# Will this change to a Trainium2 kernel pass its check?

The kernel runs 3 model parts in a row (f5, fnetb, gmlpl) on the 8 cores of one Trainium2 chip. It is written with Tile and Bass and kept as a source tree under src/, which a build step joins into one file. The check builds it, runs it in the instruction-level simulator with the race detector on, and compares the outputs with a reference. The source before the change passes.

## The change

~~~diff
--- a/src/common/norms.py
+++ b/src/common/norms.py
@@ -20,20 +20,14 @@
         rstd(self.env, self.mv[:, 1:2], self.mv[:, 1:2], self.eps)
     def center(self, out, src):
         self.nc.vector.tensor_scalar(out, src, self.mv[:, 0:1], self.mv[:, 1:2], ALU.subtract, ALU.mult)
-    def spread(self, rows, packed):
-        n, width = 128 // self.G, packed.shape[1]
-        for g in (2, 0, 3, 1) if self.G == 4 else range(self.G):
-            copy = self.nc.vector.tensor_copy if g < self.G // 2 else self.nc.scalar.copy
-            copy(rows[:, width * g:width * g + width], packed[n * g:n * g + n, :])
-    def apply(self, src, gain, bias, tmp, out=None, rows=None):
+    def apply(self, src, gain, bias, tmp, out):
         self.nc.vector.scalar_tensor_tensor(tmp, src, self.mv[:, 0:1], gain, ALU.subtract, ALU.mult)
-        if out is not None:
-            self.nc.vector.scalar_tensor_tensor(out, tmp, self.mv[:, 1:2], bias, ALU.mult, ALU.add)
-            return
-        n, width = 128 // self.G, tmp.shape[1]
-        for g in range(self.G):
-            at = slice(n * g, n * g + n)
-            self.nc.vector.scalar_tensor_tensor(rows[:, width * g:width * g + width], tmp[at], self.mv[at, 1:2], bias[at], ALU.mult, ALU.add)
+        self.nc.vector.scalar_tensor_tensor(out, tmp, self.mv[:, 1:2], bias, ALU.mult, ALU.add)
+def spread(nc, rows, groups, pieces=None, act=(2,)):
+    n, w = 128 // groups, rows.shape[1] // groups
+    for g in pieces or range(1, groups):
+        copy = nc.scalar.copy if g in act else nc.vector.tensor_copy
+        copy(rows[0:n, w * g:w * g + w], rows[n * g:n * g + n, 0:w])
 def rstd(env, out, var, eps):
     env.nc.vector.tensor_scalar(out, var, eps, None, ALU.add)
     env.nc.gpsimd.tensor_tensor(out, out, env.consts.minus_half[0:out.shape[0], 0:out.shape[1]], ALU.pow)
--- a/src/common/packed.py
+++ b/src/common/packed.py
@@ -26,8 +26,8 @@
     return mm
 def two(first, second, n_k):
     return lambda k, col, width: (first if k < n_k else second)(k % n_k, col, width)
-def row_picks(ident, src, rows, lo, width):
-    return [(ident[0:src.shape[0], rows.start:rows.stop], src[:, lo:lo + width], 0, width)]
+def row_picks(ident, src, rows, lo, width, n=64):
+    return [(ident[0:n, rows.start:rows.stop], src[0:n, lo:lo + width], 0, width)]
 def picks(ident, src, n, w, rows, lo, width):
     out, at = [], lo
     while at < lo + width:
--- a/src/f5/attention.py
+++ b/src/f5/attention.py
@@ -5,14 +5,15 @@
 from src.f5 import config as C
 UNITS = [(h, g) for g in (1, 2, 0) for h in range(2)]
 BUSY = {4: 0, 5: 1, 6: 2}
-def cols(g, q):
-    return slice(256 * g + q, 256 * g + 256, 2)
+LAST_LATE = 3
+def cols(q):
+    return slice(q, 256, 2)
 class Attention:
     def __init__(self, env, q, k, v, values):
         self.env, self.nc, self.q, self.k, self.v, self.values = env, env.nc, q, k, v, values
         self.neg, self.rec = env.sb("neg_m", [128, 12]), env.sb("rec", [128, 2, 2, 1], F32)
         self.p = [env.sb(f"p{h}", [128, 6, C.T]) for h in range(2)]
-        self.out = {g.name: env.sb(f"mix_{g.name}", [128, g.slots, 128]) for g in (C.LATE, C.EARLY)}
+        self.out = {g: env.sb(f"mix{g}", [128, 2, 128]) for g in range(3)}
         self.s_ps = [env.ps(f"s_ps{i}", 2 * i, (128, 2, 512)) for i in range(2)]
         self.e_ps = [env.ps(f"e_ps{i}", 4 + i, (128, 2, 256)) for i in range(2)]
         self.m_ps, self.o_ps = env.ps("m_ps", 6, (1, 2, 128)), env.ps("o_ps", 7)
@@ -23,7 +24,7 @@
         (h, g), ps = UNITS[unit], self.s_ps[j]
         s.need("pe", self.free.get(f"s{j}"))
         for u in range(2):
-            mm = self.nc.tensor.matmul(ps[:, u, 0:384], self.q[h][:, cols(g, j)], self.k[h][:, 384 * u:384 * u + 384], start=True, stop=True)
+            mm = self.nc.tensor.matmul(ps[:, u, 0:384], self.q[h][g][:, cols(j)], self.k[h][:, 384 * u:384 * u + 384], start=True, stop=True)
         s.need("dve", s.mark("pe", mm))
         at = 2 * unit + j
         red = self.nc.vector.tensor_reduce(self.neg[:, at:at + 1], ps[:, :, 0:384], mybir.AxisListType.XY, ALU.max, negate=True)
@@ -34,7 +35,7 @@
         for j in range(2):
             mm = self.nc.tensor.matmul(self.m_ps[:, j, :], self.neg[:, 2 * unit + j:2 * unit + j + 1], self.env.consts.ident[:], start=True, stop=True)
         s.need("act", s.mark("pe", mm))
-        row = self.q[h][64:65, 256 * g:256 * g + 256].rearrange("a (p q) -> a q p", q=2)
+        row = self.q[h][g][64:65, :].rearrange("a (p q) -> a q p", q=2)
         self.free["m"] = self.rowed[unit] = s.mark("act", self.nc.scalar.copy(row, self.m_ps[:]))
     def weights(self, s, unit, tiles):
         h, g = UNITS[unit]
@@ -45,7 +46,7 @@
             s.need("pe", self.rowed[unit], self.free.get(f"e{b}"))
             for j in range(2):
                 r = slice(128 * (i + j), 128 * (i + j) + 128)
-                mm = self.nc.tensor.matmul(self.e_ps[b][:, j, :], self.k[h][:, r], self.q[h][:, tokens], start=True, stop=True)
+                mm = self.nc.tensor.matmul(self.e_ps[b][:, j, :], self.k[h][:, r], self.q[h][g][:], start=True, stop=True)
             s.need("act", s.mark("pe", mm))
             exp = self.nc.scalar.activation(self.p[h][:, i:i + 2, tokens], self.e_ps[b][:], ACT.Exp, scale=0.125)
             self.free[f"e{b}"] = self.weighed[unit] = s.mark("act", exp)
@@ -54,21 +55,24 @@
         s.need("pe", self.weighed[unit], self.valued, self.free.get("o"))
         for j in range(2):
             for i in range(6):
-                mm = self.nc.tensor.matmul(ps[:, j, h, :], self.p[h][:, i, cols(g, j)], self.v[:, i, h, :], start=i == 0, stop=i == 5)
+                mm = self.nc.tensor.matmul(ps[:, j, h, :], self.p[h][:, i, 256 * g:256 * g + 256][:, cols(j)], self.v[:, i, h, :], start=i == 0, stop=i == 5)
         self.multiplied[unit] = s.mark("pe", mm)
     def finish(self, s, unit, out):
         ps = self.o_ps[:, 0:260].rearrange("p (q h e) -> p q h e", q=2, h=2)
         s.need("dve", self.multiplied[unit])
         s.need("dve", s.mark("dve", self.nc.vector.reciprocal(self.rec[:], ps[:, :, :, 64:65])))
         rec = self.rec[:].to_broadcast([128, 2, 2, 64])
-        div = self.nc.vector.tensor_tensor(out.rearrange("p q (h e) -> p q h e", h=2), ps[:, :, :, 0:64], rec, ALU.mult)
+        div = self.nc.vector.tensor_tensor(out[:].rearrange("p q (h e) -> p q h e", h=2), ps[:, :, :, 0:64], rec, ALU.mult)
         self.free["o"] = s.mark("dve", div)
-        return self.free["o"]
-    def run(self, extras):
-        slots = {1: self.out["late"][:, 0:2], 2: self.out["late"][:, 2:4], 0: self.out["early"][:, 0:2]}
-        extras, used = extras
-        tiles = [*self.q, *self.k, self.v, self.neg, self.rec, *self.p, *self.e_ps, self.m_ps, self.o_ps,
-                 "ident", "zeros", *self.values.tiles(), *used]
+        s.ready(self.free["o"], out)
+    def close(self, s, unit):
+        self.product(s, unit)
+        h, g = UNITS[unit]
+        if h == 1:
+            self.finish(s, unit, self.out[g])
+    def run(self):
+        tiles = [*(t for head in self.q for t in head), *self.k, self.v, self.neg, self.rec, *self.p, *self.e_ps, self.m_ps, self.o_ps,
+                 "ident", "zeros", *self.values.tiles()]
         with Section(self.env, "attention", tiles) as s:
             for j in range(2):
                 self.maximum(s, 0, j)
@@ -86,6 +90,8 @@
                     self.free["o"] = self.valued = s.mark("act", take())
                 if unit < 4:
                     self.maximum(s, unit + 2, 0)
+                if unit == LAST_LATE + 1:
+                    self.close(s, LAST_LATE)
                 if unit < 5:
                     self.append(s, unit + 1)
                 if unit < 6:
@@ -94,18 +100,11 @@
                     self.maximum(s, unit + 2, 1)
                 else:
                     s.need("pe", self.free["s0"], self.free["s1"])
-                    if unit in extras:
-                        self.free["s0"] = extras[unit](s, self.s_ps[0])
                     mm = fill(self.env, BUSY[unit], self.s_ps[1][:, 0, :])
                 if unit == 6:
                     s.ready(s.mark("pe", mm), *self.s_ps)
                     s.ready(self.free["s0"], *self.s_ps)
-                if unit >= 1:
-                    self.product(s, unit - 1)
-                if unit >= 1 and UNITS[unit - 1][0] == 1:
-                    g = UNITS[unit - 1][1]
-                    token = self.finish(s, unit - 1, slots[g])
-                    if g != 1:
-                        s.ready(token, self.out["late" if g else "early"])
+                if unit >= 1 and unit - 1 != LAST_LATE:
+                    self.close(s, unit - 1)
         return self.out
 
--- a/src/f5/block.py
+++ b/src/f5/block.py
@@ -7,16 +7,13 @@
     x = env.sb(f"x_{group.name}", [128, group.W])
     env.stream.load(x, own_rows(x, env.ins["f5_x"], group.first, group.n_sets, env.pid, group.G))
     return x
-def turned_mix(env, group, got, banks):
-    nc = env.nc
-    mixT = env.sb(f"mixT_{group.name}", [128, 8, group.rows])
-    for g in range(group.n_sets):
-        ps = env.ps(f"got_ps{g}_{group.name}", banks[g], (128, 2, 128), BF)
-        for q in range(2):
-            landed = nc.tensor.transpose(ps[:, q, :], got[:, 2 * g + q, :], env.consts.ident[:])
-        out = mixT[:, :, 32 * g:32 * g + 32].rearrange("e r (p q) -> e q r p", q=2)
-        (nc.scalar.copy if g or group is C.EARLY else nc.vector.tensor_copy)(out, ps[:].rearrange("e q (r p) -> e q r p", r=8))
-    return mixT, landed
+def turn_mix(env, group, g, got, mixT, bank):
+    nc, ps = env.nc, env.ps(f"got_ps{g}_{group.name}", bank, (128, 2, 128), BF)
+    for q in range(2):
+        landed = nc.tensor.transpose(ps[:, q, :], got[:, q, :], env.consts.ident[:])
+    out = mixT[:, :, 32 * g:32 * g + 32].rearrange("e r (p q) -> e q r p", q=2)
+    (nc.scalar.copy if g or group is C.EARLY else nc.vector.tensor_copy)(out, ps[:].rearrange("e q (r p) -> e q r p", r=8))
+    return landed
 def modulated(nc, group, scale, shift):
     n, nb = group.rows, group.W // 128
     def take(engine, j, out, turned):
@@ -28,21 +25,25 @@
                 last = nc.vector.tensor_scalar(out[:, at], turned[:, at], scale[:, kt:kt + 1], shift[:, kt:kt + 1], ALU.mult, ALU.add)
         return last
     return take
-def run(env, group, got, x, gates, columns, w, banks, keep_warm, busy, meanwhile=lambda: None):
+def run(env, group, got, x, gates, columns, w, banks, before, busy, meanwhile):
     nc, n, W, name = env.nc, group.rows, group.W, group.name
-    ps = env.ps(f"o_ps_{name}", banks[2])
-    packed.bias_first(nc, ps, group.G, W, W, w["bo"])
-    mixT, landed = turned_mix(env, group, got, banks)
-    if group is C.LATE:
-        env.stream.hold(landed)
+    mixT = env.sb(f"mixT_{name}", [128, 8, n])
+    for g, mine in enumerate(got):
+        landed = turn_mix(env, group, g, mine, mixT, banks[g])
+        if mine is got[-1]:
+            ps = env.ps(f"o_ps_{name}", banks[2])
+            packed.bias_first(nc, ps, group.G, W, W, w["bo"])
+        if group is C.LATE and mine is got[-1]:
+            env.stream.hold(landed)
+        yield
     packed.rows_by_weight(nc, ps, group.G, W, W, lambda k: mixT[:, k, :], w["wo"], 8, opens=False)
     yield
     tmp, x1 = env.fp(f"tmp_{name}", [128, W]), env.fp(f"x1_{name}", [128, W])
     nc.vector.tensor_tensor(tmp[:], ps[:, 0:W], gates[0][:], ALU.mult)
     nc.vector.tensor_tensor(x1[:], tmp[:], x[:], ALU.add)
     yield
-    warm(env, 2 if group is C.LATE else 0)
-    norm = norms.Norm(env, f"ln_{name}", group.G, C.EPS, banks[0], keep_warm)
+    warm(env, before)
+    norm = norms.Norm(env, f"ln_{name}", group.G, C.EPS, banks[0])
     norm.measure(x1[:])
     meanwhile()
     norm.root()
@@ -58,18 +59,19 @@
     ps = core.down_ps
     yield
     nc.vector.tensor_tensor(tmp[:], ps[:, 0:W], gates[1][:], ALU.mult)
-    y = env.sb(f"y_{name}", [n, 1024])
-    for lo, hi in ((0, 512), (512, 768), (768, 1024)):
-        for g in range(lo // W, -(-hi // W)):
-            a, b = max(lo, W * g), min(hi, W * g + W)
-            at, c = slice(n * g, n * g + n), slice(a - W * g, b - W * g)
-            nc.vector.tensor_tensor(y[:, a:b], tmp[at, c], x1[at, c], ALU.add)
-        if lo == 512:
+    y = env.sb(f"y_{name}", [128, 1024])
+    nc.vector.tensor_tensor(y[:, 0:W], tmp[:], x1[:], ALU.add)
+    for lo, hi in ((W, 768), (768, 1024)):
+        while lo < hi:
+            g, c = divmod(lo, W)
+            size = min(W - c, hi - lo)
+            nc.vector.tensor_copy(y[0:n, lo:lo + size], y[n * g:n * g + n, c:c + size])
+            lo += size
+        if hi == 768:
             yield y
     return y
-def store(env, group, every, first, width):
-    for g in range(group.n_sets):
-        lo = 256 * (group.first + g)
-        rows = env.outs[0][lo:lo + 256, first:first + width].rearrange("(p q) c -> p q c", q=2)
-        env.nc.sync.dma_start(rows, every[:, 2 * g:2 * g + 2, 0:width])
+def store(env, sets, first, width):
+    for g, every in sets.items():
+        rows = env.outs[0][256 * g:256 * g + 256, first:first + width].rearrange("(p q) c -> p q c", q=2)
+        env.nc.sync.dma_start(rows, every)
 
--- a/src/f5/config.py
+++ b/src/f5/config.py
@@ -21,8 +21,8 @@
 WUP = Blocks("wup", 8, HID, 1, "f5_mod", "f5_early")
 WDOWN = Blocks("wdown", 16, D, 4, ["f5_front", "f5_sent", "f5_sent", "f5_sent"], "f5_early")
 WEIGHTS = [WO, WUP, WDOWN]
-BUFFERS = {"mod_rows": ([32, 512], F32), "mod_rest": ([32, 2, 512], F32), "got_late": ([128, 4, 128], BF), "got_early": ([128, 2, 128], BF),
-           "y_late_all": ([128, 4, 768], BF)}
+BUFFERS = {"mod_rows": ([32, 512], F32), "mod_rest": ([32, 2, 512], F32), **{f"got{g}": ([128, 2, 128], BF) for g in range(3)},
+           **{f"y{g}_all": ([128, 2, 768], BF) for g in (2, 1)}}
 REST_BUFFERS = {"y_early_all": ([128, 2, 1024], BF), "y_late_end": ([128, 4, 256], BF)}
 PLAN = [
     ("condr", 256, "start", "f5_front"), ("cond_t", 512, "start", "f5_front"), ("cond_s", 512, "start", "f5_front"),
@@ -37,20 +37,21 @@
     ("rope_f", 1536, "start", "f5_qkv"), ("cosT", 1536, "f5_mod", "f5_qkv"), ("sinT", 1536, "f5_mod", "f5_qkv"),
     ("rope_c0", 768, "f5_qkv", "f5_qkv"), ("rope_c1", 768, "f5_qkv", "f5_qkv"),
     ("rope_s0", 768, "f5_qkv", "f5_qkv"), ("rope_s1", 768, "f5_qkv", "f5_qkv"),
-    ("q_a0", 1536, "x1", "f5_att"), ("q_a1", 1536, "x1", "f5_att"),
+    *((f"q_a{_h}{_g}", 512, "x1", "f5_att") for _h in range(2) for _g in range(3)),
     ("k_a0", 1536, "x1", "f5_att"), ("k_a1", 1536, "x1", "f5_att"),
     ("v_a", 1568, "x1", "f5_att"), ("neg_m", 32, "f5_att", "f5_att"),
     ("p0", 9216, "f5_att", "f5_att"), ("p1", 9216, "f5_att", "f5_att"), ("rec", 64, "f5_att", "f5_att"),
-    ("y_late_all", 6144, "start", "fn1_mix"), ("y_late_end", 2048, "fn1_mix", "gm_in"), ("y_early_all", 4096, "fn1_mix", "gm_in"),
+    ("y1_all", 3072, "start", "fn1_mix"), ("y2_all", 3072, "start", "fn1_mix"), ("y_late_end", 2048, "fn1_mix", "gm_in"), ("y_early_all", 4096, "fn1_mix", "gm_in"),
 ]
 for _g, _b in ((LATE, "f5_ffn"), (EARLY, "f5_early")):
     _n, _w = _g.name, _g.W
     PLAN += [(f"gate_a_{_n}", 4 * _w, "f5_att", _b), (f"gate_f_{_n}", 4 * _w, "f5_att", _b), (f"x_{_n}", 2 * _w, "f5_mod" if _g is LATE else "start", _b),
-             (f"mix_{_n}", 256 * _g.slots, "f5_att", "f5_out"), (f"got_{_n}", 256 * _g.slots, "start", "f5_out"),
              (f"mixT_{_n}", 16 * _g.rows, "f5_out", "f5_out"), (f"tmp_{_n}", 4 * _w, "f5_out", _b),
              (f"x1_{_n}", 4 * _w, "f5_out", _b), (f"h_{_n}", 2 * _w, "f5_out", _b),
              (f"y_{_n}", 2048, "f5_ffn", "gm_in")]
     PLAN += norms.plan(f"ln_{_n}", _g.G, "f5_out", _b) + ffn.plan(_n, _w, 2 * _w, "f5_out", _b)
+for _g in range(3):
+    PLAN += [(f"mix{_g}", 512, "f5_att", "f5_out"), (f"got{_g}", 512, "start", "f5_out")]
 PLAN += [(f"x{_i}", 2048, "start" if _i < 2 else "x0", "f5_mod") for _i in range(6)]
 PLAN += [(f"wmod{_m}", 2048, "start" if _m < 2 else "x0", "f5_mod" if _m < 2 else "f5_qkv") for _m in range(6)]
 PLAN += [(f"w{_n}", 2048, "x0", "f5_qkv") for _n in "kqv"] + [(f"w{_n}_m", 2048, "f5_qkv", "f5_att") for _n in "kqv"]
--- a/src/f5/layer.py
+++ b/src/f5/layer.py
@@ -56,43 +56,49 @@
         env.enter(name)
     rest = modulation.Rest(env, sc, w["wmod"], w["bmod"])
     k1 = projection.begin(wk, 384, 768)
+    rest.take(env)
     projection.end(k0, ck, k)
     wq = qkv.scale(env, "q", g1, 8)
     cq = qkv.column(env, "q", w["bqkv"], m0, 1)
     q1 = projection.begin(wq, 256, 512)
     projection.end(k1, ck, k)
     wv = qkv.scale(env, "v", g1, 8)
-    values = qkv.Values(env, xT, v, wv, qkv.column(env, "v", w["bqkv"], m0, 1))
+    values = qkv.Values(env, xT, v, wv, qkv.column(env, "v", w["bqkv"], m0, 3))
     values.first(2)
     q2 = projection.begin(wq, 512, 768)
     projection.end(q1, cq, q)
-    rest.take(env)
+    rest = rest.send(env, ex)
     q0 = projection.begin(wq, 0, 256)
     projection.end(q2, cq, q)
     projection.end(q0, cq, q)
-    return Attention(env, *heads, values), rest.send(env, ex)
+    return Attention(env, *heads, values), rest
 def run(env, ex):
     w = env.w
     heads = qkv.open_heads(env)
     attention, rest = head(env, ex, heads)
     env.enter("f5_att")
     gmlpl_tables.mask(env, w["gm_pos"][0])
-    side = modulation.Late(env, rest, C.LATE)
-    mixed = attention.run(side.extras())
-    columns = (side.scale, side.shift, side.scale, side.shift)
-    got = {"late": ex.scatter("got_late", mixed["late"][:])}
+    mixed = attention.run()
+    got = {g: ex.scatter(f"got{g}", mixed[g][:]) for g in (1, 2)}
     env.stream.hold(ex.cc.last_trigger)
     env.enter("f5_sent")
-    got["early"] = ex.scatter("got_early", mixed["early"][:])
-    gates = {"late": [side.gate], "early": []}
+    got[0] = ex.scatter("got0", mixed[0][:])
+    side = modulation.Late(env, rest, 3)
+    columns, gates = (side.scale, side.shift, side.scale, side.shift), {"late": [], "early": []}
     def spread(group, which, name, bank):
         gates[group.name].append(modulation.spread(env, rest, group, which, name, bank))
-    late = block.run(env, C.LATE, got["late"], w["own_late"], gates["late"], columns, w, (0, 1, 2, 3, 3, 7), 2, 4,
-                     lambda: spread(C.LATE, 5, "gate_f", 5))
-    early = block.run(env, C.EARLY, got["early"], w["own_early"], gates["early"], columns, w, (4, 5, 6, 6, 6, 0), 4, 3)
+    late = block.run(env, C.LATE, [got[1], got[2]], w["own_late"], gates["late"], columns, w, (0, 1, 2, 3, 3, 7), 3, 4,
+                     lambda: (next(early), warm(env, 2)))
+    early = block.run(env, C.EARLY, [got[0]], w["own_early"], gates["early"], columns, w, (4, 5, 6, 6, 6, 0), 0, 3, lambda: warm(env, 6))
+    next(late)
+    warm(env, 1, 5)
+    next(late)
+    spread(C.LATE, 2, "gate_a", 4)
     next(late)
     env.enter("f5_out")
+    side.finish()
     next(early)
+    spread(C.LATE, 5, "gate_f", 5)
     next(late)
     next(late)
     env.enter("f5_norm")
@@ -103,7 +109,7 @@
     spread(C.EARLY, 5, "gate_f", 2)
     warm(env, 9, 1)
     y_late = next(late)
-    every = ex.gather_rows("y_late_all", y_late[:, 0:768], (0, 1))
+    every = {s: ex.gather_rows(f"y{1 + s}_all", y_late[32 * s:32 * s + 32, 0:768]) for s in (1, 0)}
     run_to_end(late)
     for _ in range(2):
         next(early)
@@ -112,14 +118,13 @@
         fnetb_tables.columns(env, sub, 1 + sub)
     fnetb_tables.affine(env, 0, "a", (4, 5))
     w["pos"] = gmlpl_tables.token_weights(env, *w["gm_pos"])
-    warm(env, 9, 3)
     return every, y_late, early
 def send_rest(ex, y_late, y_early):
-    ex.gather_rows("y_early_all", y_early[:], (0,))
+    ex.gather_rows("y_early_all", y_early[0:32, :])
     ex.gather_rows("y_late_end", y_late[:, 768:1024], (0, 1))
 def store_late(env, every):
-    block.store(env, C.LATE, every, 0, 768)
+    block.store(env, {1 + s: every[s][:] for s in (0, 1)}, 0, 768)
 def store_rest(env, ex):
-    block.store(env, C.LATE, ex["y_late_end"], 768, 256)
-    block.store(env, C.EARLY, ex["y_early_all"], 0, 1024)
+    block.store(env, {1 + s: ex["y_late_end"][:, 2 * s:2 * s + 2, :] for s in (0, 1)}, 768, 256)
+    block.store(env, {0: ex["y_early_all"][:]}, 0, 1024)
 
--- a/src/f5/modulation.py
+++ b/src/f5/modulation.py
@@ -82,22 +82,14 @@
     nc.vector.tensor_copy(m0[:].rearrange("p (h k) -> p h k", h=2), vector(both, 0))
     return g1, m0
 class Late:
-    def __init__(self, env, rest, group):
-        self.env, self.rest, self.group = env, rest, group
-        self.both, self.scale, self.shift = env.fp("mod_c2", [128, 4, 4]), env.fp("mod_scale", [128, 8]), env.fp("mod_shift", [128, 8])
-        self.gate = env.fp(f"gate_a_{group.name}", [128, group.W])
-    def extras(self):
-        return {4: self.spread, 5: self.columns}, [self.rest, self.both, self.scale, self.shift, self.gate, "eye", "sum4_b"]
-    def columns(self, s, ps):
-        nc = self.env.nc
-        mm, reduce = columns(self.env, ps[:, 1, 0:128].rearrange("p (k r) -> p k r", k=4), self.both, self.rest[:, 0, :])
-        s.need("dve", s.mark("pe", mm))
-        s.need("dve", s.mark("dve", reduce()))
-        s.mark("dve", nc.vector.tensor_scalar(self.scale[:].rearrange("p (h k) -> p h k", h=2), vector(self.both, 1), 1.0, None, ALU.add))
-        return s.mark("dve", nc.vector.tensor_copy(self.shift[:].rearrange("p (h k) -> p h k", h=2), vector(self.both, 0)))
-    def spread(self, s, ps):
-        s.need("dve", s.mark("pe", spread_matmuls(self.env, ps[:, 0, :], self.rest, self.group, 2)))
-        return s.mark("dve", self.env.nc.vector.tensor_copy(self.gate[:], ps[:, 0, 0:self.group.W]))
+    def __init__(self, env, rest, bank):
+        self.env, self.both = env, env.fp("mod_c2", [128, 4, 4])
+        self.scale, self.shift = env.fp("mod_scale", [128, 8]), env.fp("mod_shift", [128, 8])
+        self.reduce = columns(env, env.ps("mod_c2_ps", bank, (128, 4, 32))[:], self.both, rest[:, 0, :])[1]
+    def finish(self):
+        self.reduce()
+        self.env.nc.vector.tensor_scalar(self.scale[:].rearrange("p (h k) -> p h k", h=2), vector(self.both, 1), 1.0, None, ALU.add)
+        self.env.nc.vector.tensor_copy(self.shift[:].rearrange("p (h k) -> p h k", h=2), vector(self.both, 0))
 def spread_matmuls(env, ps, rest, group, which):
     n, w = group.rows, group.W
     for i, part in enumerate(pair(rest)):
--- a/src/f5/qkv.py
+++ b/src/f5/qkv.py
@@ -24,12 +24,12 @@
     nc.scalar.copy(col[:], ps[:])
     return col
 def open_heads(env):
-    q, k = [[env.sb(f"{name}_a{h}", [128, C.T]) for h in range(2)] for name in "qk"]
-    return q, k, env.sb("v_a", [128, 6, 2, 65])
+    q = [[env.sb(f"q_a{h}{g}", [128, 256]) for g in range(3)] for h in range(2)]
+    return q, [env.sb(f"k_a{h}", [128, C.T]) for h in range(2)], env.sb("v_a", [128, 6, 2, 65])
 def fill(env, heads):
     q, k, v = heads
     env.nc.vector.memset(v[:, :, :, 64:65], 1.0)
-    for tile in (*k, *q):
+    for tile in (*k, *(t for head in q for t in head)):
         env.nc.gpsimd.memset(tile[64:128, :], 0.0)
 def row_of_ones(env, k):
     for lo in (0, 384):
@@ -72,14 +72,15 @@
                 nc.tensor.matmul(ps[:, at - lo:at - lo + size], w[:, k, :], self.xT[u][:, k, first:first + size], start=k == 0, stop=k == 7)
             at += size
         return i, ps, lo, hi
-    def end(self, begun, col, heads):
+    def end(self, begun, col, out):
         i, ps, lo, hi = begun
-        nc, n, out = self.nc, hi - lo, self.env.ps(f"rot_ps{i}", (7, 1)[i])
+        nc, n, ps2 = self.nc, hi - lo, self.env.ps(f"rot_ps{i}", (7, 1)[i])
         parts = [self.env.sb(f"rope_{name}{i}", [128, 384]) for name in "cs"]
         for part, table in zip(parts, self.tables):
             nc.vector.scalar_tensor_tensor(part[:, 0:n], ps[:, 0:n], col[:], table[:, lo:hi], ALU.add, ALU.mult)
-        nc.tensor.matmul(out[:, 0:n], self.env.consts.ident[:], parts[0][:, 0:n], start=True, stop=False)
-        nc.tensor.matmul(out[:, 0:n], self.rope[:, 0:128], parts[1][:, 0:n], start=False, stop=True)
+        nc.tensor.matmul(ps2[:, 0:n], self.env.consts.ident[:], parts[0][:, 0:n], start=True, stop=False)
+        nc.tensor.matmul(ps2[:, 0:n], self.rope[:, 0:128], parts[1][:, 0:n], start=False, stop=True)
         for h in range(2):
-            nc.scalar.copy(heads[h][0:64, lo:hi], out[64 * h:64 * h + 64, 0:n])
+            rows = out[h][lo // 256][0:64, :] if isinstance(out[h], list) else out[h][0:64, lo:hi]
+            nc.scalar.copy(rows, ps2[64 * h:64 * h + 64, 0:n])
 
--- a/src/fnetb/config.py
+++ b/src/fnetb/config.py
@@ -19,7 +19,7 @@
 FIRST_BUFFERS |= {f"m0_got{g}q{q}": ([128, D], BF) for g in (1, 0) for q in range(2)}
 LAST_BUFFERS |= {f"m1_got{g}q{q}": ([128, D], BF) for g in (1, 0) for q in range(2)}
 PLAN = [
-    ("ct_rows", 1024, "f5_mod", "f5_ffn"), ("st_rows", 1024, "f5_mod", "f5_ffn"), ("ct", 1024, "f5_out", "fn1_mix"), ("landed", 32, "fn0_mix", "fn1_mix"),
+    ("ct_rows", 1024, "f5_mod", "f5_ffn"), ("st_rows", 1024, "f5_mod", "f5_ffn"), ("ct", 1024, "f5_out", "fn1_mix"), ("landed", 32, "fn0_mix", "gm_mix"),
     ("bup_c0", 32, "f5_ffn", "f5_early"), ("bup_c1", 32, "f5_ffn", "gm_mix"),
     ("x_next", 1536, "fn0_ffn", "fn1_mix"),
 ]
@@ -34,7 +34,7 @@
                  (f"{_t}_hidT", 1536, _a, _b), *((f"{_t}_part{_q}", 1536, _a, _b) for _q in range(2)), (f"{_t}_tmp", 768, _a, _b)]
         PLAN += norms.plan(f"ln_b{_s}{_g}", 4, _a, _b)
 for _g in range(2):
-    PLAN += [(f"x1_all{_g}", 3072, "start", "fn1_mix"), (f"fn0{_g}_out", 384, "fn0_ffn", "f5_early"), (f"fn1{_g}_out", 384, "fn1_ffn", "end"), (f"y1_rows{_g}", 1536, "fn1_ffn", "end"), (f"y1_all{_g}", 3072, "fn1_mix", "end")]
+    PLAN += [(f"x1_all{_g}", 3072, "start", "fn1_mix"), (f"fn0{_g}_rows", 1536, "fn0_ffn", "f5_early"), (f"fn1{_g}_rows", 1536, "fn1_ffn", "end"), (f"y1_all{_g}", 3072, "fn1_mix", "end")]
 for _w in WEIGHTS:
     PLAN += _w.plan()
 
--- a/src/fnetb/ffn.py
+++ b/src/fnetb/ffn.py
@@ -18,17 +18,19 @@
     norm = norms.Norm(env, f"ln_b{sub}{g}", 4, C.EPS, banks[1], keep_warm, before)
     norm.measure(ps[:, 0:W])
     norm.root()
-    tmp, out = env.fp(f"{tag}_tmp", [128, W]), env.sb(f"{tag}_out", [128, W]) if sub else None
-    rows = None if sub else env.x_next[32 * g:32 * g + 32, :]
-    norm.apply(ps[:, 0:W], w[f"gb{sub}"][:], w[f"bb{sub}"][:], tmp[:], out and out[:], rows)
+    rows = env.sb(f"{tag}_rows", [128, C.D])
+    norm.apply(ps[:, 0:W], w[f"gb{sub}"][:], w[f"bb{sub}"][:], env.fp(f"{tag}_tmp", [128, W])[:], rows[:, 0:W])
     if sub == 0:
-        yield ex.gather_rows(f"x1_all{g}", rows)
+        norms.spread(nc, rows, 4)
+        every = ex.gather_rows(f"x1_all{g}", rows[0:32, :])
+        nc.scalar.copy(env.x_next[32 * g:32 * g + 32, :], rows[0:32, :])
+        yield every
     else:
-        yield out
-        result = env.sb(f"y1_rows{g}", [32, C.D])
-        for c in range(4):
-            nc.scalar.copy(result[:, W * c:W * c + W], out[32 * c:32 * c + 32, :])
-        ex.gather_rows(f"y1_all{g}", result[:])
+        yield rows
+        norms.spread(nc, rows, 4, (1, 2), (1, 2))
+        yield
+        norms.spread(nc, rows, 4, (3,), (3,))
+        ex.gather_rows(f"y1_all{g}", rows[0:32, :])
 def store(env, ex, g):
     (env.nc.sync if g else env.nc.scalar).dma_start(env.outs[1][256 * g:256 * g + 256, :].rearrange("(p q) c -> p q c", q=2), ex[f"y1_all{g}"][:])
 
--- a/src/fnetb/layer.py
+++ b/src/fnetb/layer.py
@@ -8,16 +8,17 @@
     *C.WUP[0].entries("fnetb_w_m0up"), *C.WDOWN[0].entries("fnetb_w_m0down"),
     *C.WUP[1].entries("fnetb_w_m1up"), *C.WDOWN[1].entries("fnetb_w_m1down"),
 ]
+def landed(env, values):
+    return env.nc.scalar.copy(env.sb("landed", [1, 8])[:], values)
 def resume(env, tiles, stage):
-    landed = env.sb("landed", [1, 8])
-    env.stream.hold(env.nc.scalar.copy(landed[:], tiles[-1][0:1, 0, 0:8]))
+    env.stream.hold(landed(env, tiles[-1][0:1, 0, 0:8]))
     env.enter(stage)
-def first(env, ex, every, tiles, own, meanwhile):
+def first(env, ex, every, tiles, own, begun, meanwhile):
     resume(env, tiles, "fn0_mix")
-    x1 = mixing.run(env, 0, every, tiles, own)
+    x1 = mixing.run(env, 0, every, tiles, own, begun)
     env.enter("fn0_ffn")
     env.x_next = env.sb("x_next", [64, C.D])
-    one, two = ffn.run(env, ex, 0, 1, x1, (0, 1, 2, 3, 4), keep_warm=11, before=2), ffn.run(env, ex, 0, 0, x1, (5, 6, 0, 1, 5), keep_warm=4, before=2)
+    one, two = ffn.run(env, ex, 0, 1, x1, (0, 1, 2, 3, 4), keep_warm=7, before=2), ffn.run(env, ex, 0, 0, x1, (5, 6, 0, 1, 5), keep_warm=4, before=2)
     next(one)
     next(two)
     meanwhile[0]()
--- a/src/fnetb/mixing.py
+++ b/src/fnetb/mixing.py
@@ -41,7 +41,8 @@
     norm = norms.Norm(env, f"ln_a{sub}", 2, C.EPS, 3, 6, 2)
     norm.measure(ps[:, 0:C.W])
     norm.root()
-    x1 = env.sb(f"m_rows{sub}", [64, C.D])
-    norm.apply(ps[:, 0:C.W], w[f"ga{sub}"][:], w[f"ba{sub}"][:], env.fp(f"fn_tmp{sub}", [128, C.W])[:], rows=x1)
+    x1 = env.sb(f"m_rows{sub}", [128, C.D])
+    norm.apply(ps[:, 0:C.W], w[f"ga{sub}"][:], w[f"ba{sub}"][:], env.fp(f"fn_tmp{sub}", [128, C.W])[:], x1[:, 0:C.W])
+    norms.spread(env.nc, x1, C.G)
     return x1
 
--- a/src/gmlpl/config.py
+++ b/src/gmlpl/config.py
@@ -14,7 +14,7 @@
     ("wpos", 1024, "f5_mod", "gm_mix"), ("wposT", 1024, "f5_ffn", "gm_out"), ("bpos", 512, "f5_mod", "gm_mix"),
     ("gm_gain", 32, "fn0_ffn", "gm_in"), ("gm_bias", 32, "fn0_ffn", "gm_in"), ("side_b", 1536, "fn1_ffn", "gm_in"),
     ("gate_b", 32, "fn1_ffn", "gm_mix"), ("wside_m", 4608, "f5_early", "gm_in"), ("wgate_m", 4608, "fn1_ffn", "gm_in"), ("g_s", 768, "fn1_ffn", "gm_mix"),
-    ("b_s", 768, "fn1_ffn", "gm_mix"), ("h_rows", 1536, "fn1_ffn", "gm_in"), ("h_hat", 384, "fn1_ffn", "gm_in"),
+    ("b_s", 768, "fn1_ffn", "gm_mix"), ("h_rows", 1536, "fn1_ffn", "gm_in"),
     ("h_all", 3072, "fn1_mix", "gm_in"), ("gm_xT", 3072, "gm_in", "gm_in"), ("side", 1536, "gm_in", "gm_mix"),
     ("side_st", 64, "gm_in", "gm_mix"), ("side_row", 512, "gm_in", "gm_mix"), ("side_got", 512, "fn1_mix", "gm_mix"),
     ("side_ev", 384, "gm_in", "gm_mix"), ("side_mv", 32, "gm_in", "gm_mix"), ("side_rs", 32, "gm_in", "gm_mix"), ("side_tmp", 1536, "gm_mix", "gm_mix"),
--- a/src/gmlpl/enter.py
+++ b/src/gmlpl/enter.py
@@ -16,9 +16,8 @@
     norm = norms.Norm(env, "ln_in", 4, C.EPS, 1, 4)
     norm.measure(ps[:, 0:256])
     norm.root()
-    h = env.sb("h_rows", [32, C.INPUT])
-    hat = env.sb("h_hat", [128, 192])
-    norm.center(hat[:], y1[:])
-    norm.spread(h, hat)
-    return ex.gather_rows("h_all", h[:])
+    h = env.sb("h_rows", [128, C.INPUT])
+    norm.center(h[:, 0:192], y1[:, 0:192])
+    norms.spread(env.nc, h, 4)
+    return ex.gather_rows("h_all", h[0:32, :])
 
--- a/src/gmlpl/layer.py
+++ b/src/gmlpl/layer.py
@@ -12,7 +12,7 @@
     every = enter.run(env, ex, y1)
     yield
     env.enter("gm_in")
-    b = split.Split(env, "gm", 6, (0, 1, 2, 3))
+    b = split.Split(env, "gm", 6, (0, 1, 2, 3, 4))
     side, row = spatial.side_columns(env, b, every, folded.w["side"], folded.rows)
     got = ex.gather("side_got", row[:], "R s t -> S (R s) t")
     yield
--- a/src/gmlpl/spatial.py
+++ b/src/gmlpl/spatial.py
@@ -7,13 +7,13 @@
     nc, k = env.nc, env.consts
     side, st = env.sb("side", [128, 2, C.MINE]), env.fp("side_st", [128, 2, 6])
     row = env.fp("side_row", [12, 128])
-    b.open_banks()
+    b.open_banks(5)
     with Section(env, "side", [b.xT, every, side, st, wside, bside, "ident", "ones", "eye", "zeros"]) as s:
-        tokens, taken = b.turn(s, every), []
         banks = [b.bank(s) for q in range(2)]
         for ps, i in banks:
             for part in range(2):
                 packed.full(nc, ps[:, 0:C.MINE], k.ones[0:1, 0:128], bside[:, part, :], part == 0, False)
+        tokens, taken = b.turn(s, every), []
         for q, (ps, i) in enumerate(banks):
             for j in range(6):
                 if j % 2 == 0:
--- a/src/schedule.py
+++ b/src/schedule.py
@@ -27,8 +27,11 @@
                 env.enter("x0")
                 every, late, early = f5.run(env, ex)
                 fillers = (lambda: (next(early), fnetb_tables.affine(env, 0, "b", (2, 3)),
-                                    fnetb_tables.affine(env, 1, "a", (2, 3)), warm(env, 8)), lambda: env.enter("f5_early"))
-                x = fnetb.first(env, ex, lambda s: every[:, s, :], [every], late, fillers)
+                                    fnetb_tables.affine(env, 1, "a", (2, 3)), warm(env, 2)), lambda: env.enter("f5_early"))
+                slot = lambda s: every[s // 2][:, s % 2, :]
+                begun = mixing.begin(env, 0, slot, every[1])
+                warm(env, 2, 3)
+                x = fnetb.first(env, ex, slot, [every[1], every[0]], late, begun, fillers)
                 early = run_to_end(early)
                 env.w["folded"] = gmlpl_tables.Folded(env, 1)
                 env.w["folded"].fold("side", env.w["gm_side"][0])
@@ -57,14 +60,17 @@
     gm = gmlpl.run(env, ex, y1)
     next(gm)
     next(cold)
-    warm(env, 13, 4)
+    warm(env, 3, 4)
     f5.send_rest(ex, late, early)
     next(gm)
-    next(hot, None)
+    next(hot)
     next(cold)
     next(gm)
+    next(cold)
+    f5.store_rest(env, ex)
+    fnetb.landed(env, ex["side_got"][0:1, 0:8])
+    next(hot, None)
     next(cold, None)
-    f5.store_rest(env, ex)
     next(gm)
     for g in (1, 0):
         fnetb.store_set(env, ex, g)
~~~

## Review

The diff replaces the got and mix buffers and moves rest.take, send, the Late columns and the norm rows to other places, and its hunks in src/f5/config.py edit BUFFERS and PLAN. Which start and end stages does the unchanged part of src/f5/config.py give to the tiles that the change uses earlier or later?

~~~text
$ cat -n src/f5/config.py | sed -n '1,75p'
1	from src.common import ffn, norms
2	from src.common.cores import EIGHT
3	from src.common.env import BF, F32
4	from src.common.stream import Blocks
5	T, D, HID, HEADS, DH = 768, 1024, 2048, 2, 64
6	EPS = 1e-6
7	SHARDS = {
8	    "f5_cond": (None, EIGHT), "f5_w_mod": (EIGHT, None),
9	    "f5_w_q": (None, EIGHT), "f5_w_k": (None, EIGHT), "f5_w_v": (None, EIGHT),
10	    "f5_b_q": (EIGHT,), "f5_b_k": (EIGHT,), "f5_b_v": (EIGHT,),
11	}
12	class Group:
13	    def __init__(self, name, first, n_sets):
14	        self.name, self.first, self.n_sets = name, first, n_sets
15	        self.slots = 2 * n_sets
16	        self.rows = 32 * n_sets
17	        self.G = 128 // self.rows
18	        self.W = D // self.G
19	LATE, EARLY = Group("late", 1, 2), Group("early", 0, 1)
20	WO = Blocks("wo", 8, D, 4, "f5_mod", "f5_out")
21	WUP = Blocks("wup", 8, HID, 1, "f5_mod", "f5_early")
22	WDOWN = Blocks("wdown", 16, D, 4, ["f5_front", "f5_sent", "f5_sent", "f5_sent"], "f5_early")
23	WEIGHTS = [WO, WUP, WDOWN]
24	BUFFERS = {"mod_rows": ([32, 512], F32), "mod_rest": ([32, 2, 512], F32), "got_late": ([128, 4, 128], BF), "got_early": ([128, 2, 128], BF),
25	           "y_late_all": ([128, 4, 768], BF)}
26	REST_BUFFERS = {"y_early_all": ([128, 2, 1024], BF), "y_late_end": ([128, 4, 256], BF)}
27	PLAN = [
28	    ("condr", 256, "start", "f5_front"), ("cond_t", 512, "start", "f5_front"), ("cond_s", 512, "start", "f5_front"),
29	    ("cond_c", 32, "start", "f5_qkv"), ("bmod", 2048, "start", "f5_qkv"), ("mod_mine", 2048, "start", "f5_front"),
30	    ("mod_mine_b", 4096, "f5_mod", "f5_qkv"), ("vT0", 768, "f5_qkv", "f5_att"), ("vT1", 768, "f5_qkv", "f5_att"), ("mod_rows", 2048, "start", "f5_qkv"), ("mod_rest", 4096, "start", "f5_ffn"),
31	    ("mod_c", 64, "f5_mod", "f5_qkv"), ("mod1", 32, "f5_mod", "f5_qkv"), ("mod0", 32, "f5_mod", "f5_qkv"),
32	    ("mod_c2", 64, "f5_att", "f5_att"), ("mod_scale", 32, "f5_att", "f5_early"), ("mod_shift", 32, "f5_att", "f5_early"),
33	    ("x_st0", 64, "start", "f5_qkv"), ("x_st1", 64, "start", "f5_qkv"), ("x_mv0", 32, "start", "f5_qkv"), ("x_mv1", 32, "start", "f5_qkv"),
34	    ("xhat0", 2048, "x0", "f5_mod"), ("xhat1", 2048, "x0", "f5_mod"), ("xT0", 6144, "x0", "f5_att"), ("xT1", 6144, "x0", "f5_att"),
35	    ("bqkv", 768, "start", "f5_qkv"), ("c_q", 32, "f5_mod", "f5_qkv"), ("c_k", 32, "f5_mod", "f5_qkv"), ("c_v", 32, "f5_mod", "f5_att"),
36	    ("cs", 768, "start", "f5_qkv"), ("csT", 1536, "f5_mod", "f5_qkv"), ("rope", 768, "f5_mod", "f5_qkv"),
37	    ("rope_f", 1536, "start", "f5_qkv"), ("cosT", 1536, "f5_mod", "f5_qkv"), ("sinT", 1536, "f5_mod", "f5_qkv"),
38	    ("rope_c0", 768, "f5_qkv", "f5_qkv"), ("rope_c1", 768, "f5_qkv", "f5_qkv"),
39	    ("rope_s0", 768, "f5_qkv", "f5_qkv"), ("rope_s1", 768, "f5_qkv", "f5_qkv"),
40	    ("q_a0", 1536, "x1", "f5_att"), ("q_a1", 1536, "x1", "f5_att"),
41	    ("k_a0", 1536, "x1", "f5_att"), ("k_a1", 1536, "x1", "f5_att"),
42	    ("v_a", 1568, "x1", "f5_att"), ("neg_m", 32, "f5_att", "f5_att"),
43	    ("p0", 9216, "f5_att", "f5_att"), ("p1", 9216, "f5_att", "f5_att"), ("rec", 64, "f5_att", "f5_att"),
44	    ("y_late_all", 6144, "start", "fn1_mix"), ("y_late_end", 2048, "fn1_mix", "gm_in"), ("y_early_all", 4096, "fn1_mix", "gm_in"),
45	]
46	for _g, _b in ((LATE, "f5_ffn"), (EARLY, "f5_early")):
47	    _n, _w = _g.name, _g.W
48	    PLAN += [(f"gate_a_{_n}", 4 * _w, "f5_att", _b), (f"gate_f_{_n}", 4 * _w, "f5_att", _b), (f"x_{_n}", 2 * _w, "f5_mod" if _g is LATE else "start", _b),
49	             (f"mix_{_n}", 256 * _g.slots, "f5_att", "f5_out"), (f"got_{_n}", 256 * _g.slots, "start", "f5_out"),
50	             (f"mixT_{_n}", 16 * _g.rows, "f5_out", "f5_out"), (f"tmp_{_n}", 4 * _w, "f5_out", _b),
51	             (f"x1_{_n}", 4 * _w, "f5_out", _b), (f"h_{_n}", 2 * _w, "f5_out", _b),
52	             (f"y_{_n}", 2048, "f5_ffn", "gm_in")]
53	    PLAN += norms.plan(f"ln_{_n}", _g.G, "f5_out", _b) + ffn.plan(_n, _w, 2 * _w, "f5_out", _b)
54	PLAN += [(f"x{_i}", 2048, "start" if _i < 2 else "x0", "f5_mod") for _i in range(6)]
55	PLAN += [(f"wmod{_m}", 2048, "start" if _m < 2 else "x0", "f5_mod" if _m < 2 else "f5_qkv") for _m in range(6)]
56	PLAN += [(f"w{_n}", 2048, "x0", "f5_qkv") for _n in "kqv"] + [(f"w{_n}_m", 2048, "f5_qkv", "f5_att") for _n in "kqv"]
57	for _w in WEIGHTS:
58	    PLAN += _w.plan()
~~~

The lines show mod_c2 planned from f5_att to f5_att at line 32, while the diff builds Late after env.enter("f5_sent") and calls side.finish after f5_out. Following enter and fp from the diff: where are stages defined and tiles placed?

~~~text
$ grep -rnE 'def (enter|fp|sb|ps|place|retire|warm|fill|gather|gather_rows|scatter|begin|open_banks|bank|hold|landed|finish|turn|ready|need)\b|STAGES|"f5_sent"|"f5_norm"|BUFFERS|mixing\.begin|open_banks' src
src/gmlpl/config.py:12:BUFFERS = {"h_all": ([128, 2, INPUT], BF), "side_got": ([96, 128], F32), **{f"gm_gotq{q}": ([128, D], BF) for q in range(2)}, **{f"y2_all{h}": ([128, 2, D // 2], BF) for h in range(2)}}
src/gmlpl/layer.py:20:    b.open_banks(3)
src/gmlpl/leave.py:8:    b.open_banks()
src/gmlpl/leave.py:12:def finish(env, ex, got, bout, y1):
src/gmlpl/spatial.py:10:    b.open_banks()
src/schedule.py:11:STAGES = ["start", "x0", "x1", "f5_mod", "f5_front", "f5_qkv", "f5_att", "f5_sent", "f5_out", "f5_norm", "f5_ffn",
src/schedule.py:17:        env = Env(tc, ins, outs, Arena(sbuf, psum, plan, STAGES, LIMIT))
src/schedule.py:25:            with round_of(env, {**f5_config.BUFFERS, **fnetb_config.FIRST_BUFFERS}) as ex:
src/schedule.py:35:                begun = mixing.begin(env, 1, x[0], x[1][0])
src/schedule.py:37:            with round_of(env, {**f5_config.REST_BUFFERS, **fnetb_config.LAST_BUFFERS, **gmlpl_config.BUFFERS}) as ex:
src/common/warm.py:2:def warm(env, n, bank=BANK):
src/common/warm.py:5:def fill(env, n, ps):
src/common/section.py:40:    def need(self, engine, *tokens):
src/common/section.py:51:    def ready(self, token, *tiles):
src/common/arena.py:53:    def bank(self, name, first, shape=(128, 512), dtype=mybir.dt.float32):
src/common/split.py:9:    def open_banks(self, n=4):
src/common/split.py:12:    def bank(self, s):
src/common/split.py:18:    def turn(self, s, every):
src/common/split.py:62:    b.open_banks()
src/common/split.py:66:    b.open_banks()
src/common/split.py:75:    b.open_banks()
src/common/stream.py:34:    def hold(self, ins):
src/common/consts.py:60:    def finish(self, env, full):
src/common/env.py:10:    def enter(self, stage):
src/common/env.py:14:    def sb(self, name, shape, dtype=BF):
src/common/env.py:16:    def fp(self, name, shape):
src/common/env.py:18:    def ps(self, name, bank, shape=(128, 512), dtype=F32):
src/common/ffn.py:16:    def open_banks(self, up=True, down=True):
src/common/ffn.py:22:    def turn(self, s, src, blocks, out, tokens, take=None):
src/common/ffn.py:69:        self.open_banks()
src/common/ffn.py:77:        self.open_banks(down=False)
src/common/ffn.py:81:        self.open_banks(up=False)
src/common/exchange.py:15:    def gather(self, name, in_, pattern, **sizes):
src/common/exchange.py:17:    def gather_rows(self, name, rows, sets=(0,)):
src/common/exchange.py:21:    def scatter(self, name, in_):
src/fnetb/mixing.py:6:def begin(env, sub, every, tile):
src/fnetb/config.py:17:FIRST_BUFFERS = {f"{name}{g}": GATHERED for g in (1, 0) for name in ("m0_all", "x1_all")}
src/fnetb/config.py:18:LAST_BUFFERS = {f"{name}{g}": GATHERED for g in (1, 0) for name in ("m1_all", "y1_all")}
src/fnetb/config.py:19:FIRST_BUFFERS |= {f"m0_got{g}q{q}": ([128, D], BF) for g in (1, 0) for q in range(2)}
src/fnetb/config.py:20:LAST_BUFFERS |= {f"m1_got{g}q{q}": ([128, D], BF) for g in (1, 0) for q in range(2)}
(51 lines in all)
~~~

The grep showed the stage list at src/schedule.py line 11, with f5_sent and f5_out right after f5_att, the use of Arena at line 17, and a function bank in src/common/arena.py. Taken from that hit: how does Arena place a planned tile, and what happens when a tile is opened or used outside its planned stages?

~~~text
$ cat -n src/common/arena.py | sed -n '1,75p'
1	import random
2	from concourse import mybir
3	ALIGN = 32
4	BANK = 2048
5	SEEDS = 60
6	def haste(placed, at, size, a, b):
7	    cost = 0
8	    for lo, hi, x, y in placed:
9	        if lo < at + size and at < hi:
10	            gap = a - y if y < a else x - b
11	            cost += {1: 8, 2: 3, 3: 1}.get(gap, 0)
12	    return cost
13	def fit(plan, stages, order, limit):
14	    placed, out, total = [], {}, 0
15	    for i in order:
16	        name, size, first, last = plan[i]
17	        a, b = stages.index(first), stages.index(last)
18	        size, at = -(-size // ALIGN) * ALIGN, 0
19	        for lo, hi, x, y in sorted(placed):
20	            if x <= b and a <= y and lo < at + size and at < hi:
21	                at = hi
22	        if at + size > limit:
23	            return None
24	        total += haste(placed, at, size, a, b)
25	        placed.append((at, at + size, a, b))
26	        out[name] = at
27	    return total, out
28	def solve(plan, stages, limit):
29	    assert len({e[0] for e in plan}) == len(plan), "two entries share a name"
30	    assert all(stages.index(a) <= stages.index(b) for _, _, a, b in plan), "an entry ends before it starts"
31	    fits = []
32	    for seed in range(SEEDS):
33	        rnd = random.Random(seed)
34	        weight = [e[1] * (1 + (0.5 * rnd.random() if seed else 0)) for e in plan]
35	        fits.append(fit(plan, stages, sorted(range(len(plan)), key=lambda i: -weight[i]), limit))
36	    fits = [f for f in fits if f]
37	    assert fits, f"no fit within {limit}; bytes per stage: {peaks(plan, stages)}"
38	    return min(fits, key=lambda f: f[0])[1]
39	def peaks(plan, stages):
40	    return {s: sum(size for _, size, a, b in plan if stages.index(a) <= i <= stages.index(b)) for i, s in enumerate(stages)}
41	class Arena:
42	    def __init__(self, sbuf, psum, plan, stages, limit):
43	        self.sbuf, self.psum = sbuf, psum
44	        self.offsets = solve(plan, stages, limit)
45	        self.sizes = {name: size for name, size, _, _ in plan}
46	    def tile(self, name, shape, dtype):
47	        words = 1
48	        for n in shape[1:]:
49	            words *= n
50	        size = words * mybir.dt.size(dtype)
51	        assert size <= self.sizes[name], f"{name}: {size} bytes, {self.sizes[name]} planned"
52	        return self.sbuf.tile(shape, dtype, name=name, offset=self.offsets[name])
53	    def bank(self, name, first, shape=(128, 512), dtype=mybir.dt.float32):
54	        return self.psum.tile(list(shape), dtype, name=name, offset=first * BANK)
~~~

fit keeps tiles on separate bytes where their planned stages overlap (lines 13 to 27), and tile (lines 46 to 52) checks size but no stage, so mod_c2, opened after f5_sent and reduced after f5_out, may lie on tiles planned from there. Open hazards: those bytes, the split got and y queues, PSUM banks, SBUF shifts. Which entries name f5_att, f5_sent or f5_out?

~~~text
$ grep -rnE '"(f5_sent|f5_out|f5_att)"|STAGES|def plan|env\.enter\(' src
src/gmlpl/layer.py:14:    env.enter("gm_in")
src/gmlpl/layer.py:25:    env.enter("gm_mix")
src/schedule.py:11:STAGES = ["start", "x0", "x1", "f5_mod", "f5_front", "f5_qkv", "f5_att", "f5_sent", "f5_out", "f5_norm", "f5_ffn",
src/schedule.py:17:        env = Env(tc, ins, outs, Arena(sbuf, psum, plan, STAGES, LIMIT))
src/schedule.py:26:                env.consts = consts.Consts(env, lambda: env.enter("start"))
src/schedule.py:27:                env.enter("x0")
src/schedule.py:30:                                    fnetb_tables.affine(env, 1, "a", (2, 3)), warm(env, 8)), lambda: env.enter("f5_early"))
src/schedule.py:42:    env.enter("fn1_ffn")
src/common/stream.py:56:    def plan(self):
src/common/ffn.py:85:def plan(tag, width, hidden, first, last):
src/common/norms.py:40:def plan(tag, groups, first, last):
src/fnetb/config.py:11:COS_D = Blocks("cd", 6, D, 3, "f5_out", "fn1_mix")
src/fnetb/config.py:12:SIN_D = Blocks("sd", 6, D, 3, "f5_out", "fn1_mix")
src/fnetb/config.py:22:    ("ct_rows", 1024, "f5_mod", "f5_ffn"), ("st_rows", 1024, "f5_mod", "f5_ffn"), ("ct", 1024, "f5_out", "fn1_mix"), ("landed", 32, "fn0_mix", "fn1_mix"),
src/fnetb/layer.py:14:    env.enter(stage)
src/fnetb/layer.py:18:    env.enter("fn0_ffn")
src/f5/config.py:20:WO = Blocks("wo", 8, D, 4, "f5_mod", "f5_out")
src/f5/config.py:22:WDOWN = Blocks("wdown", 16, D, 4, ["f5_front", "f5_sent", "f5_sent", "f5_sent"], "f5_early")
src/f5/config.py:30:    ("mod_mine_b", 4096, "f5_mod", "f5_qkv"), ("vT0", 768, "f5_qkv", "f5_att"), ("vT1", 768, "f5_qkv", "f5_att"), ("mod_rows", 2048, "start", "f5_qkv"), ("mod_rest", 4096, "start", "f5_ffn"),
src/f5/config.py:32:    ("mod_c2", 64, "f5_att", "f5_att"), ("mod_scale", 32, "f5_att", "f5_early"), ("mod_shift", 32, "f5_att", "f5_early"),
src/f5/config.py:34:    ("xhat0", 2048, "x0", "f5_mod"), ("xhat1", 2048, "x0", "f5_mod"), ("xT0", 6144, "x0", "f5_att"), ("xT1", 6144, "x0", "f5_att"),
src/f5/config.py:35:    ("bqkv", 768, "start", "f5_qkv"), ("c_q", 32, "f5_mod", "f5_qkv"), ("c_k", 32, "f5_mod", "f5_qkv"), ("c_v", 32, "f5_mod", "f5_att"),
src/f5/config.py:40:    ("q_a0", 1536, "x1", "f5_att"), ("q_a1", 1536, "x1", "f5_att"),
src/f5/config.py:41:    ("k_a0", 1536, "x1", "f5_att"), ("k_a1", 1536, "x1", "f5_att"),
src/f5/config.py:42:    ("v_a", 1568, "x1", "f5_att"), ("neg_m", 32, "f5_att", "f5_att"),
src/f5/config.py:43:    ("p0", 9216, "f5_att", "f5_att"), ("p1", 9216, "f5_att", "f5_att"), ("rec", 64, "f5_att", "f5_att"),
src/f5/config.py:48:    PLAN += [(f"gate_a_{_n}", 4 * _w, "f5_att", _b), (f"gate_f_{_n}", 4 * _w, "f5_att", _b), (f"x_{_n}", 2 * _w, "f5_mod" if _g is LATE else "start", _b),
src/f5/config.py:49:             (f"mix_{_n}", 256 * _g.slots, "f5_att", "f5_out"), (f"got_{_n}", 256 * _g.slots, "start", "f5_out"),
src/f5/config.py:50:             (f"mixT_{_n}", 16 * _g.rows, "f5_out", "f5_out"), (f"tmp_{_n}", 4 * _w, "f5_out", _b),
src/f5/config.py:51:             (f"x1_{_n}", 4 * _w, "f5_out", _b), (f"h_{_n}", 2 * _w, "f5_out", _b),
src/f5/config.py:53:    PLAN += norms.plan(f"ln_{_n}", _g.G, "f5_out", _b) + ffn.plan(_n, _w, 2 * _w, "f5_out", _b)
src/f5/config.py:56:PLAN += [(f"w{_n}", 2048, "x0", "f5_qkv") for _n in "kqv"] + [(f"w{_n}_m", 2048, "f5_qkv", "f5_att") for _n in "kqv"]
src/f5/layer.py:36:        env.enter(name)
src/f5/layer.py:56:        env.enter(name)
src/f5/layer.py:78:    env.enter("f5_att")
src/f5/layer.py:85:    env.enter("f5_sent")
src/f5/layer.py:94:    env.enter("f5_out")
src/f5/layer.py:98:    env.enter("f5_norm")
src/f5/layer.py:101:    env.enter("f5_ffn")
~~~

Entries starting at f5_sent or f5_out include three wdown blocks, cd and sd (src/fnetb/config.py lines 11 and 12), mixT, tmp, x1, h, ln and ffn tiles; those may lie on mod_c2. Blocks and hold come from src/common/stream.py: when does the stream open and fill a block after enter?

~~~text
$ cat -n src/common/stream.py | sed -n '1,80p'
1	from concourse import mybir
2	from src.common.env import F32
3	RING = 14
4	RUN = 1024
5	SHORT = 256
6	BIAS_ROWS = {
7	    "bout": ("bias", 0, 0, 1024),
8	    "bo": ("bias", 0, 1024, 1024), "bup": ("bias", 32, 0, 2048),
9	    "bdown": ("bias", 32, 2048, 1024), "bup0": ("bias", 0, 2048, 384), "bup1": ("bias", 0, 2432, 384),
10	    "bdown0": ("bias", 64, 0, 768), "bdown1": ("bias", 64, 768, 768),
11	    "bside": ("bias_gm", 0, 0, 384), "bgate": ("bias_gm", 0, 384, 384),
12	    **{f"{kind}{sub}": ("norms", 32 * sub, 768 * i, 768) for sub in range(2) for i, kind in enumerate(("ga", "ba", "gb", "bb"))},
13	    "g_in": ("norms", 64, 0, 1024), "b_in": ("norms", 64, 1024, 1024), "g_s": ("norms", 64, 2048, 384), "b_s": ("norms", 64, 2432, 384),
14	}
15	BIAS_BYTES = {"bias": 6144, "bias_gm": 1536, "norms": 6144}
16	class Stream:
17	    def __init__(self, env):
18	        self.env = env
19	        self.sems = [env.tc.alloc_semaphore(f"stream{i}") for i in range(RING)]
20	        self.n, self.gate = 0, None
21	    def load(self, tile, pieces, engine=None, run=None):
22	        if engine is self.env.nc.gpsimd:
23	            for dst, src in pieces:
24	                engine.dma_start(dst, src)
25	            return
26	        sem, gate, self.gate = self.sems[self.n % RING], self.gate, None
27	        self.n += 1
28	        with self.env.tc.tile_critical(name=f"load{self.n}", done={(sem, 16 * len(pieces)): [tile[:]]}) as section:
29	            if gate is not None:
30	                info = mybir.DependencyInfo(mybir.DependencyClass.Sync, mybir.DependencyReason.DATA)
31	                self.env.tc.add_manual_dep(section, gate.ins.name, info, reason="the exchange has the DMA engines first")
32	            for dst, src in pieces:
33	                (engine or self.env.nc.sync).dma_start(dst, src, max_dma_last_dim=run).then_inc(sem, 16)
34	    def hold(self, ins):
35	        self.gate = ins
36	    def row(self, name, src):
37	        tile_name, line, at, width = BIAS_ROWS[name]
38	        tile = self.env.bias[tile_name]
39	        view = tile[line:line + 1, at:at + width]
40	        engine = self.env.nc.gpsimd if tile_name == "norms" else self.env.nc.sync
41	        engine.dma_start(view, src.rearrange("(a n) -> a n", a=1))
42	        return Row(tile, view, self.env.consts.ones[line:line + 1, :])
43	class Row:
44	    def __init__(self, tile, view, ones):
45	        self.tile, self.view, self._ones = tile, view, ones
46	    def __call__(self, col, width):
47	        return self.view[:, col:col + width]
48	    def ones(self, n):
49	        return self._ones[:, 0:n]
50	class Blocks:
51	    def __init__(self, name, n_k, width, step, first, last):
52	        self.name, self.n_k, self.width, self.step, self.last = name, n_k, width, step, last
53	        n = n_k // step
54	        self.first = [first] * n if isinstance(first, str) else first
55	        self.tiles = [None] * n
56	    def plan(self):
57	        return [(f"{self.name}.{i}", 2 * self.step * self.width, first, self.last) for i, first in enumerate(self.first)]
58	    def entries(self, key, engine=None):
59	        stages = list(dict.fromkeys(self.first))
60	        return [(stage, self.name, lambda env, stage=stage: self.load(env, env.ins[key], stage, engine)) for stage in stages]
61	    def some(self, key, tiles):
62	        return self.first[tiles[0]], self.name, lambda env: self.load(env, env.ins[key], tiles=tiles)
63	    def load(self, env, src, stage=None, engine=None, tiles=None):
64	        for i, first in enumerate(self.first):
65	            if i in tiles if tiles else stage in (None, first):
66	                lo, tile = 128 * self.step * i, env.sb(f"{self.name}.{i}", [128, self.step, self.width])
67	                rows = src[lo:lo + 128 * self.step, :].rearrange("(k p) n -> p k n", p=128)
68	                run = None
69	                if self.step == 1 and self.width > RUN:
70	                    tile_view, rows = tile[:, 0, :], rows[:, 0, :]
71	                    run = max(r for r in (512, 768, 1024) if self.width % r == 0)
72	                env.stream.load(tile, [(tile[:] if run is None else tile_view, rows)], engine and getattr(env.nc, engine), run)
73	                self.tiles[i] = tile
74	        return self
75	    def __call__(self, k, col, width):
76	        return self.tiles[k // self.step][:, k % self.step, col:col + width]
77	def spread_row(env, name, row, groups, bank):
78	    width = row.view.shape[1] // groups
79	    t, ps, n = env.sb(name, [128, width]), env.ps(f"{name}_ps", bank), 128 // groups
80	    for g in range(groups):
~~~

Blocks.load opens each block with env.sb when enter runs (lines 63 to 73), and Stream.load gates the next load that is not on gpsimd on the held instruction (lines 22 to 31). So cd and sd open at enter("f5_out"), before side.finish. Following the offset argument of Arena.tile into lib: what does opening a tile over another live tile do?

~~~text
$ grep -rnE '(offset: |offset=|overlap|evict|released tile|after release|stale|def release|deadlock|Deadlock|cycle)' lib/concourse
(library or docs, not printed)
~~~

The lib hits listed deadlock names in tile_scheduler_rust.pyi (lines 6, 110, 141) and release_reaches_alloc in tile_pool_deps_rust.pyi (line 15), but did not show what opening a tile over another does. In the pages on Tile: how does a pool with given offsets treat an older tile on the same bytes?

~~~text
$ grep -rnE '(same bytes|takes? (the|its) (place|bytes|slot)|offset=|at an offset|released|earlier tile|older tile|old tile|is dead|overlapping tile|tiles? that overlap|waits? for (the|its) release)' docs
(library or docs, not printed)
~~~

The grep pointed to docs/trainium-docs/programming-models/02-tile.md, lines 48 to 65, on hand-placed tiles: the first write of such a tile waits for the last use of tiles written before it on the shared bytes, and a deadlock message is described. Which rule covers the first write of a newer tile on an older tile's bytes?

~~~text
$ cat -n docs/trainium-docs/programming-models/02-tile.md | sed -n '46,68p'
(library or docs, not printed)
~~~

For tiles placed with offset=, docs line 48 has a tile's first write held back until earlier-written tiles on its bytes are used for the last time; line 62 has the compile refuse one instruction that reads a tile and writes another on shared bytes. mod_c2's first write comes after the enter("f5_out") loads. From COS_D, SIN_D, y1 and row_picks in printed lines: who loads and uses them?

~~~text
$ grep -rnE 'COS_D|SIN_D|WDOWN\b|wdown|row_picks|[^_.]y1\b|mod_c2|def columns|mixing\.(begin|run)|"ct"|LIMIT' src
src/gmlpl/layer.py:9:def run(env, ex, y1):
src/gmlpl/layer.py:12:    every = enter.run(env, ex, y1)
src/gmlpl/layer.py:29:    leave.finish(env, ex, got, w["gm_out"][1], y1)
src/gmlpl/leave.py:12:def finish(env, ex, got, bout, y1):
src/gmlpl/leave.py:14:    split.fold(env, lambda g: banks[g % 2], got, C.D, bout, residual(env, y1))
src/gmlpl/enter.py:6:def residual(env, y1):
src/gmlpl/enter.py:7:    return lambda g: packed.picks(env.consts.ident, y1, 32, 192, range(32), column(g), 256)
src/gmlpl/enter.py:8:def run(env, ex, y1):
src/gmlpl/enter.py:10:    terms = [residual(env, y1)(g) for g in range(4)]
src/gmlpl/enter.py:21:    norm.center(hat[:], y1[:])
src/schedule.py:13:LIMIT = 212800
src/schedule.py:17:        env = Env(tc, ins, outs, Arena(sbuf, psum, plan, STAGES, LIMIT))
src/schedule.py:35:                begun = mixing.begin(env, 1, x[0], x[1][0])
src/schedule.py:40:                tail(env, ex, mixing.run(env, 1, *x, begun), late, early)
src/schedule.py:56:    y1 = next(hot)
src/schedule.py:57:    gm = gmlpl.run(env, ex, y1)
src/common/split.py:59:def block_in_steps(env, tag, every, wup, bup, wdown, width, banks):
src/common/split.py:67:    with Section(env, f"{tag}_1", [b.xT, hidT, wup, bup, wdown]) as s:
src/common/split.py:68:        b.partial(s, parts, hidT, wdown, width, b.inner(s, hidT, wup, 6, bup, [], range(2, 3)))
src/common/split.py:72:def block(env, tag, every, wup, bup, wdown, width, banks):
src/common/split.py:76:    with Section(env, tag, [b.xT, hidT, every, wup, bup, wdown, "ident"]) as s:
src/common/split.py:78:        b.partial(s, parts, hidT, wdown, width, b.inner(s, hidT, wup, 6, bup, tokens))
src/common/packed.py:29:def row_picks(ident, src, rows, lo, width):
src/common/ffn.py:62:    def downs(self, s, gelu, outs, wdown, bdown, n_k, extra=None):
src/common/ffn.py:66:        mm = packed.rows_by_weight(self.nc, self.down_ps, self.G, self.W, self.W, pick(self.hidT, self.G, self.H // 128), wdown, n_k, extra=extra, opens=False)
src/common/ffn.py:68:    def run(self, x, wup, bup, n_up, wdown, bdown, n_down, extra=None, take=None, uses=(), warm=0, busy=0):
src/common/ffn.py:70:        tiles = [self.xT, self.hid, self.hidT, *self.t_ps, *self.up_ps, self.down_ps, x, bup, wdown, bdown, "ident", *uses]
src/common/ffn.py:74:            self.downs(s, gelu, outs, wdown, bdown, n_down, extra)
src/common/ffn.py:75:    def run_in_two(self, x, wup, bup, n_up, wdown, bdown, n_down, take, uses, busy=0):
src/common/ffn.py:83:        with Section(self.env, self.tag + "_down", [self.hid, self.hidT, *self.t_ps, self.down_ps, wdown, bdown, "ident"]) as s:
src/common/ffn.py:84:            self.downs(s, None, [], wdown, bdown, n_down)
src/fnetb/mixing.py:7:    ps, ct = [env.ps(f"u_ps{sub}{i}", i, (128, 3, 128)) for i in range(2)], env.w["ct"]
src/fnetb/mixing.py:20:    with Section(env, f"mixing{sub}", [uT, *ps, out, w["ct"], w["cd"], w["sd"], own, *(tiles[1:] if begun else tiles), "ident"]) as s:
src/fnetb/mixing.py:26:                    angles = w["ct"][:, slot].rearrange("p h i -> p (h i)")
src/fnetb/mixing.py:32:        residual = lambda g: packed.row_picks(ident, own, range(64), C.W * g, C.W)
src/fnetb/config.py:11:COS_D = Blocks("cd", 6, D, 3, "f5_out", "fn1_mix")
src/fnetb/config.py:12:SIN_D = Blocks("sd", 6, D, 3, "f5_out", "fn1_mix")
src/fnetb/config.py:14:WDOWN = [Blocks(f"wdown{s}", 3, D, 3, ("fn0_mix", "fn1_mix")[s], ("f5_early", "gm_mix")[s]) for s in range(2)]
src/fnetb/config.py:15:WEIGHTS = [COS_D, SIN_D, *WUP, *WDOWN]
src/fnetb/config.py:22:    ("ct_rows", 1024, "f5_mod", "f5_ffn"), ("st_rows", 1024, "f5_mod", "f5_ffn"), ("ct", 1024, "f5_out", "fn1_mix"), ("landed", 32, "fn0_mix", "fn1_mix"),
(57 lines in all)
~~~

The grep showed mixing's Section at src/fnetb/mixing.py line 20 uses cd and sd, while y1 is read through packed.picks (src/gmlpl/enter.py line 7), whose body stays unread, and directly by norm.center (line 21). From mixing.begin in the diff and that Section: where are cd and sd last used, what does begin open before fn0_mix, and do the slots match the dictionary?

~~~text
$ cat -n src/fnetb/mixing.py | sed -n '1,50p'
1	from src.common import norms, packed
2	from src.common.section import Section
3	from src.common.warm import warm
4	from src.fnetb import config as C
5	HALVES = ((0, 1, 2, 6, 7, 8), (3, 4, 5, 9, 10, 11))
6	def begin(env, sub, every, tile):
7	    ps, ct = [env.ps(f"u_ps{sub}{i}", i, (128, 3, 128)) for i in range(2)], env.w["ct"]
8	    with Section(env, f"mixing{sub}_1", [*ps, ct, tile]) as s:
9	        for half in range(2):
10	            for j in range(3):
11	                f = 128 * (3 * half + j)
12	                for slot in (2, 3):
13	                    mm = env.nc.tensor.matmul(ps[half][:, j, :], every(slot)[:, f:f + 128], ct[:, slot].rearrange("p h i -> p (h i)"), start=j == 0 and slot == 2, stop=False)
14	        s.mark("pe", mm)
15	    return ps
16	def products(env, sub, every, tiles, own, begun=None):
17	    nc, w, ident = env.nc, env.w, env.consts.ident
18	    uT, ps = env.sb(f"uT{sub}", [128, 6, 128]), begun or [env.ps(f"u_ps{sub}{i}", i, (128, 3, 128)) for i in range(2)]
19	    out, ready = env.ps(f"y_ps{sub}", 2), []
20	    with Section(env, f"mixing{sub}", [uT, *ps, out, w["ct"], w["cd"], w["sd"], own, *(tiles[1:] if begun else tiles), "ident"]) as s:
21	        for half in range(2):
22	            for j in range(3):
23	                f = 128 * (3 * half + j)
24	                slots = (0, 1) if begun else (2, 3, 0, 1)
25	                for slot in slots:
26	                    angles = w["ct"][:, slot].rearrange("p h i -> p (h i)")
27	                    mm = nc.tensor.matmul(ps[half][:, j, :], every(slot)[:, f:f + 128], angles, start=slot == 2, stop=slot == 1 and (j == 2 or not begun))
28	            engine, copy = (("act", nc.scalar.copy), ("dve", nc.vector.tensor_copy))[half]
29	            s.need(engine, s.mark("pe", mm))
30	            ready.append(s.mark(engine, copy(uT[:, 3 * half:3 * half + 3, :], ps[half][:])))
31	        lhs = lambda k: uT[:, k % 6, 64 * (k // 6):64 * (k // 6) + 64]
32	        residual = lambda g: packed.row_picks(ident, own, range(64), C.W * g, C.W)
33	        for half, ks in enumerate(HALVES):
34	            s.need("pe", ready[half])
35	            mm = packed.rows_by_weight(nc, out, C.G, C.W, C.W, lhs, packed.two(w["cd"], w["sd"], 6), 12, ks=ks,
36	                                       extra=residual if half else None, opens=not half, closes=bool(half))
37	        s.mark("pe", mm)
38	    return out
39	def run(env, sub, every, tiles, own, begun=None):
40	    ps, w = products(env, sub, every, tiles, own, begun), env.w
41	    norm = norms.Norm(env, f"ln_a{sub}", 2, C.EPS, 3, 6, 2)
42	    norm.measure(ps[:, 0:C.W])
43	    norm.root()
44	    x1 = env.sb(f"m_rows{sub}", [64, C.D])
45	    norm.apply(ps[:, 0:C.W], w[f"ga{sub}"][:], w[f"ba{sub}"][:], env.fp(f"fn_tmp{sub}", [128, C.W])[:], rows=x1)
46	    return x1
~~~

Lines 20 to 37 show cd and sd used by the mixing product after the gathered late rows; begin (lines 6 to 15) reads slots 2 and 3, which are every[1], and allocates PSUM banks 0 and 1. From env.enter and env.fp in the diff: does enter load the stage's blocks at once, and does the pool tile open at the planned offset unchecked?

~~~text
$ cat -n src/common/env.py | sed -n '1,40p'
1	from concourse import mybir
2	BF, F32 = mybir.dt.bfloat16, mybir.dt.float32
3	ACT, ALU = mybir.ActivationFunctionType, mybir.AluOpType
4	class Env:
5	    def __init__(self, tc, ins, outs, arena):
6	        self.tc, self.nc, self.ins, self.outs, self.arena = tc, tc.nc, ins, outs, arena
7	        self.pid = tc.nc.sync.partition_id()
8	        self.consts = self.stream = None
9	        self.loads, self.w = [], {}
10	    def enter(self, stage):
11	        for first, name, load in self.loads:
12	            if first == stage:
13	                self.w[name] = load(self)
14	    def sb(self, name, shape, dtype=BF):
15	        return self.arena.tile(name, shape, dtype)
16	    def fp(self, name, shape):
17	        return self.arena.tile(name, shape, F32)
18	    def ps(self, name, bank, shape=(128, 512), dtype=F32):
19	        return self.arena.bank(name, bank, shape, dtype)
~~~

The lines showed that enter runs a matching load at once (lines 10 to 13), and fp takes the planned offset with no stage check. From the diff's hunk in src/f5/modulation.py: does columns write mod_c2 when Late is built, or when reduce runs in side.finish, and do mod_scale and mod_shift come from it?

~~~text
$ cat -n src/f5/modulation.py | sed -n '46,112p'
46	    product.weights(sc, w)
47	    mine = env.fp("mod_mine", [128, 512])
48	    env.nc.scalar.copy(mine[:], product.ps[:])
49	    return mine
50	def send(ex, mine):
51	    return ex.gather("mod_rows", mine[0:128:32, :], "R j c -> S (R j) c")
52	class Rest:
53	    def __init__(self, env, sc, w, b):
54	        self.products = [Product(env, f"mod_ps_{i}", (4, 0)[i], which) for i, which in enumerate((ROWS, COLUMNS))]
55	        for product in self.products:
56	            product.bias(b)
57	            product.weights(sc, w)
58	    def take(self, env):
59	        self.mine = env.fp("mod_mine_b", [128, 2, 512])
60	        env.nc.scalar.copy(pair(self.mine)[0], self.products[0].ps[:])
61	        env.nc.scalar.copy(self.mine[:, 0, :], self.products[1].ps[:])
62	    def send(self, env, ex):
63	        high, low = pair(self.mine)
64	        env.nc.vector.tensor_tensor(low, self.products[0].ps[:], high, ALU.subtract)
65	        return ex.gather("mod_rest", self.mine[0:128:32, :, :], "R j b c -> S (R j) b c")
66	def pair(tile):
67	    both = tile[:, 1, :].bitcast(BF)
68	    return both[:, 0:512], both[:, 512:1024]
69	def columns(env, ps, out, rows, turned=False):
70	    nc = env.nc
71	    for k in range(4):
72	        block = rows[:, k:512:4] if turned else rows[:, 128 * k:128 * k + 128]
73	        mm = nc.tensor.transpose(ps[:, k, :], block, env.consts.ident_f[0:32, 0:32])
74	    return mm, lambda: nc.vector.tensor_reduce(out[:], ps.rearrange("p k (r j) -> p k j r", j=4), mybir.AxisListType.X, ALU.add)
75	def vector(out, m):
76	    return out[:].rearrange("p k (m h) -> p m h k", m=2)[:, m]
77	def gain_and_shift(env, rows):
78	    nc, both = env.nc, env.fp("mod_c", [128, 4, 4])
79	    columns(env, env.ps("mod_c_ps", 1, (128, 4, 32))[:], both, rows[:], turned=True)[1]()
80	    g1, m0 = env.fp("mod1", [128, 8]), env.sb("mod0", [128, 8])
81	    nc.vector.tensor_scalar(g1[:].rearrange("p (h k) -> p h k", h=2), vector(both, 1), 1.0, None, ALU.add)
82	    nc.vector.tensor_copy(m0[:].rearrange("p (h k) -> p h k", h=2), vector(both, 0))
83	    return g1, m0
84	class Late:
85	    def __init__(self, env, rest, group):
86	        self.env, self.rest, self.group = env, rest, group
87	        self.both, self.scale, self.shift = env.fp("mod_c2", [128, 4, 4]), env.fp("mod_scale", [128, 8]), env.fp("mod_shift", [128, 8])
88	        self.gate = env.fp(f"gate_a_{group.name}", [128, group.W])
89	    def extras(self):
90	        return {4: self.spread, 5: self.columns}, [self.rest, self.both, self.scale, self.shift, self.gate, "eye", "sum4_b"]
91	    def columns(self, s, ps):
92	        nc = self.env.nc
93	        mm, reduce = columns(self.env, ps[:, 1, 0:128].rearrange("p (k r) -> p k r", k=4), self.both, self.rest[:, 0, :])
94	        s.need("dve", s.mark("pe", mm))
95	        s.need("dve", s.mark("dve", reduce()))
96	        s.mark("dve", nc.vector.tensor_scalar(self.scale[:].rearrange("p (h k) -> p h k", h=2), vector(self.both, 1), 1.0, None, ALU.add))
97	        return s.mark("dve", nc.vector.tensor_copy(self.shift[:].rearrange("p (h k) -> p h k", h=2), vector(self.both, 0)))
98	    def spread(self, s, ps):
99	        s.need("dve", s.mark("pe", spread_matmuls(self.env, ps[:, 0, :], self.rest, self.group, 2)))
100	        return s.mark("dve", self.env.nc.vector.tensor_copy(self.gate[:], ps[:, 0, 0:self.group.W]))
101	def spread_matmuls(env, ps, rest, group, which):
102	    n, w = group.rows, group.W
103	    for i, part in enumerate(pair(rest)):
104	        for g in range(group.G):
105	            half, at = divmod(w * g, 512)
106	            j = 2 * ROWS.index(which) + half
107	            mm = env.nc.tensor.matmul(ps[g * n:g * n + n, 0:w], env.consts.sum4_b[0:32, j:j + 1].to_broadcast([32, n]), part[:, at:at + w], start=i == 0, stop=i == 1)
108	    return mm
109	def spread(env, rest, group, which, name, bank):
110	    ps, out = env.ps(f"{name}_ps_{group.name}", bank), env.fp(f"{name}_{group.name}", [128, group.W])
111	    spread_matmuls(env, ps[:], rest, group, which)
112	    env.nc.scalar.copy(out[:], ps[:, 0:group.W])
~~~

The lines showed that columns (69 to 74) writes mod_c2 in the returned reduction, so its first write moves to side.finish, after enter("f5_out"). Overlap with cd, sd or wdown is open because the packed offsets were not printed. PSUM reuse, the packed.picks body, generator counts and other queues stay open. Does the changed kernel build and pass?

## Verdict

1. The change builds Late after enter("f5_sent") and runs side.finish after enter("f5_out"). mod_c2 is still planned f5_att to f5_att (src/f5/config.py 32).
2. Before, its reduction ran inside the attention Section (modulation.py 91 to 97), within that stage.
3. fit keeps tiles on separate bytes where their planned stages overlap (arena.py 13 to 27); tile and env.fp check no stage. So mod_c2 may lie under wdown.1 to wdown.3 (f5_sent), or cd and sd (f5_out, src/fnetb/config.py 11 and 12).
4. enter loads at once (env.py 10 to 13; stream.py 63 to 73). columns writes mod_c2 in the later reduction (modulation.py 74), so those loads likely come first.
5. For tiles placed with offset=, Tile holds back a tile's first write until earlier-written tiles on its bytes are used for the last time (02-tile.md 48). For cd or sd this is likely in mixing (mixing.py 35), which needs gathered late rows; those need the scale and shift that side.finish makes from mod_c2. That closes a cycle. wdown gives a like cycle through the FFN.
6. Offsets were not printed, so the overlap is open, but likely: large tiles start just as the attention tiles end. Closed: begin reads slots 2 and 3, which are every[1] (mixing.py 12 and 13). Open: PSUM reuse, queue order, generator counts, the picks body and the SBUF fit. The mod_c2 cycle weighs most.

Forecast: deadlock.

## The check

~~~text
tile_stack_f5_fnetb_gmlpl.py: 34 modules, 1741 lines
E   concourse.bass_interp.DeadlockException: Deadlock detected!
E   Tile mod_c2_1107 (needed by I-1172, InstTensorReduce from src/f5/modulation.py:74) is waiting for a slot of tag 'offset=71744 bytes=64 bufs=1 align_bytes=32' of pool 'sbuf' (bufs=1); live tiles on the bytes of that tag's free slots: sd.0_1162.
E   Tile wup0.0_1507 (needed by I-3269, InstRemoteWaitInc from src/common/stream.py:28) is waiting for a slot of tag 'offset=99840 bytes=4608 bufs=1 align_bytes=32' of pool 'sbuf' (bufs=1); live tiles on the bytes of that tag's free slots: gate_a_late_1130, gate_f_late_1186, mixT_early_1175.
E   If tiles on the same bytes must be live at the same time, give one of them other bytes, for example with offset= or a larger ring window.
Core 0 deadlocked waiting for tile slot mod_c2_1107 (space=SB, bytes=8192, tag=Some("offset=71744 bytes=64 bufs=1 align_bytes=32_sbuf_95")) in I-1172
Core 0 deadlocked waiting for tile slot wup0.0_1507 (space=SB, bytes=589824, tag=Some("offset=99840 bytes=4608 bufs=1 align_bytes=32_sbuf_95")) in I-3269
(cores stuck: [0]; every core's waits and its program are in check.log)
1 failed
~~~

## Finding the cause

The build refused: mod_c2, wanted by the reduction at src/f5/modulation.py line 74, waits for bytes held by sd.0, as weighed; wup0.0 also waits, on gate and mixT tiles. From those names: in which order does the changed src/f5/layer.py enter stages and open and use Late?

~~~text
$ cat -n src/f5/layer.py | sed -n '72,130p'
72	    projection.end(q2, cq, q)
73	    projection.end(q0, cq, q)
74	    return Attention(env, *heads, values), rest
75	def run(env, ex):
76	    w = env.w
77	    heads = qkv.open_heads(env)
78	    attention, rest = head(env, ex, heads)
79	    env.enter("f5_att")
80	    gmlpl_tables.mask(env, w["gm_pos"][0])
81	    mixed = attention.run()
82	    got = {g: ex.scatter(f"got{g}", mixed[g][:]) for g in (1, 2)}
83	    env.stream.hold(ex.cc.last_trigger)
84	    env.enter("f5_sent")
85	    got[0] = ex.scatter("got0", mixed[0][:])
86	    side = modulation.Late(env, rest, 3)
87	    columns, gates = (side.scale, side.shift, side.scale, side.shift), {"late": [], "early": []}
88	    def spread(group, which, name, bank):
89	        gates[group.name].append(modulation.spread(env, rest, group, which, name, bank))
90	    late = block.run(env, C.LATE, [got[1], got[2]], w["own_late"], gates["late"], columns, w, (0, 1, 2, 3, 3, 7), 3, 4,
91	                     lambda: (next(early), warm(env, 2)))
92	    early = block.run(env, C.EARLY, [got[0]], w["own_early"], gates["early"], columns, w, (4, 5, 6, 6, 6, 0), 0, 3, lambda: warm(env, 6))
93	    next(late)
94	    warm(env, 1, 5)
95	    next(late)
96	    spread(C.LATE, 2, "gate_a", 4)
97	    next(late)
98	    env.enter("f5_out")
99	    side.finish()
100	    next(early)
101	    spread(C.LATE, 5, "gate_f", 5)
102	    next(late)
103	    next(late)
104	    env.enter("f5_norm")
105	    next(late)
106	    env.consts.finish(env, w["late consts"])
107	    env.enter("f5_ffn")
108	    spread(C.EARLY, 2, "gate_a", 3)
109	    spread(C.EARLY, 5, "gate_f", 2)
110	    warm(env, 9, 1)
111	    y_late = next(late)
112	    every = {s: ex.gather_rows(f"y{1 + s}_all", y_late[32 * s:32 * s + 32, 0:768]) for s in (1, 0)}
113	    run_to_end(late)
114	    for _ in range(2):
115	        next(early)
116	    w["ct"] = fnetb_tables.token_tables(env, w["ct_rows"])
117	    for sub in range(2):
118	        fnetb_tables.columns(env, sub, 1 + sub)
119	    fnetb_tables.affine(env, 0, "a", (4, 5))
120	    w["pos"] = gmlpl_tables.token_weights(env, *w["gm_pos"])
121	    return every, y_late, early
122	def send_rest(ex, y_late, y_early):
123	    ex.gather_rows("y_early_all", y_early[0:32, :])
124	    ex.gather_rows("y_late_end", y_late[:, 768:1024], (0, 1))
125	def store_late(env, every):
126	    block.store(env, {1 + s: every[s][:] for s in (0, 1)}, 0, 768)
127	def store_rest(env, ex):
128	    block.store(env, {1 + s: ex["y_late_end"][:, 2 * s:2 * s + 2, :] for s in (0, 1)}, 768, 256)
129	    block.store(env, {0: ex["y_early_all"][:]}, 0, 1024)
~~~

The build message names mod_c2, sd.0, wup0.0, gate_a_late, gate_f_late and mixT_early as the waiting and live tiles. In the log's dump of the stuck core: which instruction or load stands on each of those tiles, and is the second wait only downstream of the first?

~~~text
$ grep -rnE 'mod_c2|wup0\.0|sd\.0|mixT_early|gate_f_late|gate_a_late' check.log
6633:Core 0 deadlocked waiting for tile slot mod_c2_1107 (space=SB, bytes=8192, tag=Some("offset=71744 bytes=64 bufs=1 align_bytes=32_sbuf_95")) in instruction I-1172
6634:Core 0 deadlocked waiting for tile slot wup0.0_1507 (space=SB, bytes=589824, tag=Some("offset=99840 bytes=4608 bufs=1 align_bytes=32_sbuf_95")) in instruction I-3269
7157:I-1165:  SP DMACopy out=[sym_ap(sd.0_1162)] in=[sym_ap(fnetb_sin_d)] queue=qSPDynamicHW mode=Copy oob_is_err=True cce_op=AluOpType.bypass single_packet=False ant_dge_precooked=True  update:S[stream3]+=16 layer=timed_kernel
7299:I-1510:  SP DMACopy out=[sym_ap(wup0.0_1507)] in=[sym_ap(fnetb_w_m0up)] queue=qSPDynamicHW mode=Copy oob_is_err=True cce_op=AluOpType.bypass single_packet=False ant_dge_precooked=True  update:S[stream5]+=16 layer=timed_kernel
7331:I-1550:  PE Matmult no_sync_deps=[I-1549] out=[sym_ap(y_ps0_1524)] in=[sym_ap(sd.0_1162), sym_ap(uT0_1523)] start_tensor_calc=False stop_tensor_calc=False tile_size=(128, 64) tile_position=(0, 0)  layer=timed_kernel
7332:I-1551:  PE Matmult no_sync_deps=[I-1550] out=[sym_ap(y_ps0_1524)] in=[sym_ap(sd.0_1162), sym_ap(uT0_1523)] start_tensor_calc=False stop_tensor_calc=False tile_size=(128, 64) tile_position=(0, 64)  layer=timed_kernel
7333:I-1552:  PE Matmult no_sync_deps=[I-1551] out=[sym_ap(y_ps0_1524)] in=[sym_ap(sd.0_1162), sym_ap(uT0_1523)] start_tensor_calc=False stop_tensor_calc=False tile_size=(128, 64) tile_position=(0, 0)  layer=timed_kernel
7334:I-1553:  PE Matmult no_sync_deps=[I-1552] out=[sym_ap(y_ps0_1524)] in=[sym_ap(sd.0_1162), sym_ap(uT0_1523)] start_tensor_calc=False stop_tensor_calc=False tile_size=(128, 64) tile_position=(0, 64)  layer=timed_kernel
7335:I-1554:  PE Matmult no_sync_deps=[I-1553] out=[sym_ap(y_ps0_1524)] in=[sym_ap(sd.0_1162), sym_ap(uT0_1523)] start_tensor_calc=False stop_tensor_calc=False tile_size=(128, 64) tile_position=(0, 0)  layer=timed_kernel
7336:I-1555:  PE Matmult no_sync_deps=[I-1554] out=[sym_ap(y_ps0_1524)] in=[sym_ap(sd.0_1162), sym_ap(uT0_1523)] start_tensor_calc=False stop_tensor_calc=False tile_size=(128, 64) tile_position=(0, 64)  layer=timed_kernel
7440:I-1739:  PE Matmult no_sync_deps=[I-1738] out=[sym_ap(fn01_ps3_1717)] in=[sym_ap(fn01_xT_1710), sym_ap(wup0.0_1507)] start_tensor_calc=True stop_tensor_calc=False tile_size=(128, 128) tile_position=(0, 0)  layer=timed_kernel
7441:I-1740:  PE Matmult no_sync_deps=[I-1739] out=[sym_ap(fn01_ps3_1717)] in=[sym_ap(fn01_xT_1710), sym_ap(wup0.0_1507)] start_tensor_calc=False stop_tensor_calc=False tile_size=(128, 128) tile_position=(0, 0)  layer=timed_kernel
7443:I-1742:  PE Matmult no_sync_deps=[I-1741] out=[sym_ap(fn01_ps3_1717)] in=[sym_ap(fn01_xT_1710), sym_ap(wup0.0_1507)] start_tensor_calc=False stop_tensor_calc=False tile_size=(128, 128) tile_position=(0, 0)  layer=timed_kernel
[cut]
~~~

The message gives the slot tag of wup0.0 as 4608 bytes and puts it on bytes of late gates and mixT_early, which src/f5/config.py plans to f5_ffn and f5_out. From that name: which stages does the changed src/fnetb/config.py plan for wup0, and does that overlap their stages?

~~~text
$ cat -n src/fnetb/config.py | sed -n '8,40p'
8	SHARDS = {}
9	for _s in range(2):
10	    SHARDS |= {f"fnetb_w_m{_s}up": (None, EIGHT), f"fnetb_b_m{_s}up": (EIGHT,), f"fnetb_w_m{_s}down": (EIGHT, None)}
11	COS_D = Blocks("cd", 6, D, 3, "f5_out", "fn1_mix")
12	SIN_D = Blocks("sd", 6, D, 3, "f5_out", "fn1_mix")
13	WUP = [Blocks(f"wup{s}", 6, MINE, 6, ("fn0_mix", "fn0_rest")[s], ("f5_early", "gm_mix")[s]) for s in range(2)]
14	WDOWN = [Blocks(f"wdown{s}", 3, D, 3, ("fn0_mix", "fn1_mix")[s], ("f5_early", "gm_mix")[s]) for s in range(2)]
15	WEIGHTS = [COS_D, SIN_D, *WUP, *WDOWN]
16	GATHERED = [128, 2, D], BF
17	FIRST_BUFFERS = {f"{name}{g}": GATHERED for g in (1, 0) for name in ("m0_all", "x1_all")}
18	LAST_BUFFERS = {f"{name}{g}": GATHERED for g in (1, 0) for name in ("m1_all", "y1_all")}
19	FIRST_BUFFERS |= {f"m0_got{g}q{q}": ([128, D], BF) for g in (1, 0) for q in range(2)}
20	LAST_BUFFERS |= {f"m1_got{g}q{q}": ([128, D], BF) for g in (1, 0) for q in range(2)}
21	PLAN = [
22	    ("ct_rows", 1024, "f5_mod", "f5_ffn"), ("st_rows", 1024, "f5_mod", "f5_ffn"), ("ct", 1024, "f5_out", "fn1_mix"), ("landed", 32, "fn0_mix", "gm_mix"),
23	    ("bup_c0", 32, "f5_ffn", "f5_early"), ("bup_c1", 32, "f5_ffn", "gm_mix"),
24	    ("x_next", 1536, "fn0_ffn", "fn1_mix"),
25	]
26	for _s, _m, _end in ((0, "fn0_mix", "f5_early"), (1, "fn1_mix", "gm_mix")):
27	    PLAN += [(f"uT{_s}", 1536, _m, _m), (f"fn_tmp{_s}", 1536, _m, _m), (f"m_rows{_s}", 1536, _m, _end), (f"m_out{_s}", 768, _m, _m)] + norms.plan(f"ln_a{_s}", G, _m, _m)
28	    PLAN += [(f"{_k}_a{_s}", 768, ("f5_ffn", "fn0_ffn")[_s], _m) for _k in "gb"] + [(f"{_k}_b{_s}", 384, ("fn0_ffn", "fn1_ffn")[_s], _end) for _k in "gb"]
29	    for _g in (1, 0):
30	        _a, _b = (("fn0_ffn", "f5_early"), ("fn1_ffn", "gm_mix" if _g == 0 else "fn1_ffn"))[_s]
31	        _first = "start" if _s == 0 else "fn1_mix"
32	        _t = f"fn{_s}{_g}"
33	        PLAN += [(f"m{_s}_all{_g}", 3072, _first, _b), *((f"m{_s}_got{_g}q{_q}", 1536, _first, _b) for _q in range(2)), (f"{_t}_xT", 3072, _a, _b),
34	                 (f"{_t}_hidT", 1536, _a, _b), *((f"{_t}_part{_q}", 1536, _a, _b) for _q in range(2)), (f"{_t}_tmp", 768, _a, _b)]
35	        PLAN += norms.plan(f"ln_b{_s}{_g}", 4, _a, _b)
36	for _g in range(2):
37	    PLAN += [(f"x1_all{_g}", 3072, "start", "fn1_mix"), (f"fn0{_g}_rows", 1536, "fn0_ffn", "f5_early"), (f"fn1{_g}_rows", 1536, "fn1_ffn", "end"), (f"y1_all{_g}", 3072, "fn1_mix", "end")]
38	for _w in WEIGHTS:
39	    PLAN += _w.plan()
~~~

The log shows I-1172 (DVE TensorReduce into mod_c2) stuck on the tile slot, and sd.0 filled by DMA I-1165 and last read, among the lines shown, by matmuls up to I-1555 of mixing. wup0 is planned from fn0_mix, and the late gates end at f5_ffn and mixT_early at f5_out, so the second wait is likely downstream. Does a plan entry matching the new use of mod_c2 clear the build?

The message names mod_c2, wanted by the TensorReduce of src/f5/modulation.py line 74, waiting at offset 71744 for bytes held by sd.0. The plan still ends mod_c2 at f5_att (src/f5/config.py line 32), so the arena may give its bytes to sd.0, planned from f5_out. The change moved the reduction from the attention Section to side.finish (src/f5/layer.py line 99), after enter("f5_out") on line 98 has loaded sd.0. The slot is therefore held until the last use of sd.0 in mixing. That product needs the gathered late rows, whose FFN needs mod_scale and mod_shift made from mod_c2, so the waits form a cycle. wup0.0 waits for the late gates and mixT_early, whose uses are likely held up behind the same reduction.

~~~diff
--- a/src/f5/config.py
+++ b/src/f5/config.py
@@ -29,7 +29,7 @@
     ("cond_c", 32, "start", "f5_qkv"), ("bmod", 2048, "start", "f5_qkv"), ("mod_mine", 2048, "start", "f5_front"),
     ("mod_mine_b", 4096, "f5_mod", "f5_qkv"), ("vT0", 768, "f5_qkv", "f5_att"), ("vT1", 768, "f5_qkv", "f5_att"), ("mod_rows", 2048, "start", "f5_qkv"), ("mod_rest", 4096, "start", "f5_ffn"),
     ("mod_c", 64, "f5_mod", "f5_qkv"), ("mod1", 32, "f5_mod", "f5_qkv"), ("mod0", 32, "f5_mod", "f5_qkv"),
-    ("mod_c2", 64, "f5_att", "f5_att"), ("mod_scale", 32, "f5_att", "f5_early"), ("mod_shift", 32, "f5_att", "f5_early"),
+    ("mod_c2", 64, "f5_sent", "f5_out"), ("mod_scale", 32, "f5_att", "f5_early"), ("mod_shift", 32, "f5_att", "f5_early"),
     ("x_st0", 64, "start", "f5_qkv"), ("x_st1", 64, "start", "f5_qkv"), ("x_mv0", 32, "start", "f5_qkv"), ("x_mv1", 32, "start", "f5_qkv"),
     ("xhat0", 2048, "x0", "f5_mod"), ("xhat1", 2048, "x0", "f5_mod"), ("xT0", 6144, "x0", "f5_att"), ("xT1", 6144, "x0", "f5_att"),
     ("bqkv", 768, "start", "f5_qkv"), ("c_q", 32, "f5_mod", "f5_qkv"), ("c_k", 32, "f5_mod", "f5_qkv"), ("c_v", 32, "f5_mod", "f5_att"),
~~~

With mod_c2 planned from f5_sent to f5_out, the arena keeps it apart from sd, cd and wdown blocks, so the reduction should get its slot and the wait of wup0.0 likely clears too. The build likely completes and the kernel likely passes; PSUM reuse and the picks body were not checked.

~~~text
tile_stack_f5_fnetb_gmlpl.py: 34 modules, 1741 lines
Relative error of output 0 in the simulator: 2.405e-03
Relative error of output 1 in the simulator: 4.561e-03
Relative error of output 2 in the simulator: 6.136e-03
1 passed
~~~

## Why

The change moved the reduction that first writes mod_c2 (I-1172) into side.finish, after enter("f5_out") has issued the load of sd.0, while mod_c2 stayed planned for f5_att alone. src/common/arena.py separates tiles by planned stages, and these two shared bytes. By 02-tile.md, the first write of a tile placed with offset= waits for the last use of tiles written earlier on its bytes. Mixing reads sd.0 and needs late rows built with scales and shifts from mod_c2: a cycle, refused by Tile's scheduler. Planning mod_c2 from f5_sent to f5_out, the one edit, made the kernel pass; the runs do not isolate which end mattered or how wup0.0's wait arose.

In these runs the build failed where mod_c2's first write came after its planned stages, and the kernel passed where they covered it.

Read before the verdict: src/f5/config.py:1-75, src/common/arena.py:1-75, src/common/stream.py:1-80, docs/trainium-docs/programming-models/02-tile.md:46-68, src/fnetb/mixing.py:1-50, src/common/env.py:1-40, src/f5/modulation.py:46-112.
